# Will this change to a Trainium2 kernel pass its check?

The kernel runs 3 model parts in a row (loftr, citri, dsdec) on the 8 cores of one Trainium2 chip. It is written with Tile and Bass and kept as a source tree under src/, which a build step joins into one file. The check builds it, runs it in the instruction-level simulator with the race detector on, and compares the outputs with a reference. The source before the change passes.

## The change

~~~diff
--- a/src/citri/conv.py
+++ b/src/citri/conv.py
@@ -1,13 +1,7 @@
 from src.citri.config import CONV_N, FIRST, OWN_IN, OWN_OUT, TAPS
 from src.common.ops import OP, spread
 BANKS = (0, 1, 7)
-def diagonals(k, n, b):
-    k.nc.vector.wait_ge(k.act, n.act)
-    k.nc.vector.wait_ge(k.pool, 2)
-    for j in range(TAPS):
-        k.nc.vector.tensor_scalar(k.a.diag[:, b, j, :], k.a.ident[:], k.a.vc2[:, j * 8 + b:j * 8 + b + 1], None, OP.mult).then_inc(k.dve, 1)
-    return n._replace(dve=n.dve + TAPS)
-def diagonals_on_pool(k, n, blocks, act):
+def diagonals(k, n, blocks, act):
     k.nc.gpsimd.wait_ge(k.act, act)
     for b in blocks:
         taps = k.a.vc2[:, 0:88].rearrange("p (j b) -> p j b", b=8)[:, :, b]
@@ -16,17 +10,15 @@
     return n._replace(pool=n.pool + len(blocks))
 def edges(k, n):
     nc, a = k.nc, k.a
-    nc.gpsimd.wait_ge(k.act, n.act)
-    nc.gpsimd.wait_ge(k.dve, n.dve)
+    for engine, sem, first, m, e in ((nc.vector, k.dve, 128, 5, 2), (nc.gpsimd, k.pool, 122, 6, 3)):
+        engine.wait_ge(k.act, n.act)
+        engine.wait_ge(k.dve, n.dve)
+        engine.tensor_scalar(a.y0c[:, :, first:first + m], a.y0c[:, :, first:first + m], a.edge[:, e:e + 1], None, OP.mult).then_inc(sem, 1)
     at = 0
     for first, m in (*OWN_IN, (150, 32)):
         nc.gpsimd.tensor_copy(a.y0o[:, :, at:at + m], a.y0c[:, :, first:first + m]).then_inc(k.pool, 1)
         at += m
-    nc.vector.wait_ge(k.act, n.act)
-    nc.vector.wait_ge(k.dve, n.dve)
-    for first, m, e in ((128, 5, 2), (122, 6, 3)):
-        nc.vector.tensor_scalar(a.y0c[:, :, first:first + m], a.y0c[:, :, first:first + m], a.edge[:, e:e + 1], None, OP.mult).then_inc(k.dve, 1)
-    return n._replace(dve=n.dve + 2, pool=n.pool + 3)
+    return n._replace(dve=n.dve + 1, pool=n.pool + 4)
 def run(k, n):
     nc, a = k.nc, k.a
     for b in range(8):
--- a/src/citri/load.py
+++ b/src/citri/load.py
@@ -1,5 +1,5 @@
 from src.common import consts, stream
-WUP, WDOWN, WSQ, WEX = 6, (10, 11, 14, 15), 12, 13
+WUP, WDOWN, WSQ, WEX = 4, (8, 9, 12, 13), 10, 11
 PIECES = ((0, 6), (6, 8), (8, 12), (12, 16))
 def second(k, start, counts):
     a, ins = k.a, k.ins
@@ -13,7 +13,8 @@
     consts.rows(k.nc.gpsimd, k.small[2], k.a.vr2b, [k.ins["citri_" + v] for v in ("g_a0", "b_a0", "b_up0", "b_down0", "b_sq0", "b_ex0", "ls0")])
 def taps(k, n):
     k.nc.tensor.wait_ge(k.small[1], 16)
-    return consts.turn(k, n, k.a.vr2, 88, 6, k.a.vc2[:, 0:88])
+    k.nc.tensor.wait_ge(k.act, n.act)
+    return consts.turn(k, n, k.a.vr2, 88, 0, k.a.vc2[:, 0:88])
 def columns(k, n):
     k.nc.tensor.wait_ge(k.small[2], 112)
     n = consts.turn(k, n, k.a.vr2b, 57, 2, k.a.vc2[:, 88:145])
--- a/src/citri/norm.py
+++ b/src/citri/norm.py
@@ -1,6 +1,6 @@
 from src.citri import conv
 from src.citri.config import VEC
-from src.common import norms
+from src.common import consts, norms
 def run(k, n, pe):
     nc, a = k.nc, k.a
     for i, (engine, copy, sem) in enumerate(((nc.scalar, nc.scalar.copy, k.act), (nc.vector, nc.vector.tensor_copy, k.dve), (nc.scalar, nc.scalar.copy, k.act))):
@@ -8,13 +8,16 @@
         for src, b, c, m in conv.parts(a, i):
             copy(a.ub[:, b, c], src).then_inc(sem, 1)
     n = n._replace(act=n.act + 4, dve=n.dve + 2)
+    consts.warm(k, 2, 8)
     nc.tensor.wait_ge(k.act, n.act)
     nc.tensor.wait_ge(k.dve, n.dve)
     n = norms.mean(k, n, a.ones10[:], 2, 128, [a.ub[:, b, :] for b in range(8)], a.mu2[:])
+    consts.warm(k, 6, 24)
     spans = (slice(0, 3), slice(3, 6), slice(6, 8))
     n = norms.center(k, n, [(src, a.c2[:, b, c], a.mu2[:, c], m) for i in range(3) for src, b, c, m in conv.parts(a, i)],
                      [(a.c2[:, s, :], a.c2q[:, s, :], 2 * i + 2) for i, s in enumerate(spans)])
     n = norms.deviation(k, n, a.ones10[:], 3, 128, [(a.c2q[:, b, :], n.act - 2 + b // 3) for b in range(8)], a.eps[:, 1:2], a.rs3[:])
+    consts.warm(k, 6, 18)
     g, s = VEC["g_a"], VEC["b_a"]
     return norms.scale(k, n, a.c2, a.rs3[:], a.h3, ((0, 1, 2, 3), (4, 5, 6, 7)), a.vc2[:, g:g + 8], a.vc2[:, s:s + 8])
 
--- a/src/common/arena.py
+++ b/src/common/arena.py
@@ -12,8 +12,8 @@
     return out, base
 CONST = [
     ("ident", [128, 128], BF), ("ones5", [128, 128], BF), ("ones10", [128, 128], BF), ("ones11", [128, 128], BF),
-    ("onesrow", [1, 512], BF), ("edge", [128, 4], F32), ("eps", [128, 2], F32), ("brow", [1, 4, 512], BF),
-    ("vr1", [36, 128], BF), ("vc1", [128, 36], F32), ("vr2", [88, 128], BF), ("vr2b", [57, 128], BF), ("vc2", [128, 145], F32),
+    ("e0", [128, 182], BF), ("edge", [128, 4], F32), ("eps", [128, 2], F32), ("brow", [128, 4, 512], BF),
+    ("vr1", [8, 128], BF), ("vr1b", [20, 128], BF), ("vc1", [128, 28], F32), ("vr2", [88, 128], BF), ("vr2b", [57, 128], BF), ("vc2", [128, 145], F32),
     ("vr3", [32, 128], BF), ("vc3", [128, 32], F32), ("turn", [64, 64], BF), ("gc", [6, 512], BF), ("cs", [64, 2], F32), ("csb", [64, 2], BF),
 ]
 ACT1 = [
--- a/src/common/consts.py
+++ b/src/common/consts.py
@@ -4,16 +4,23 @@
 from src.loftr.config import ROWS
 def fixed(k, n):
     nc, a = k.nc, k.a
-    for t, v in ((a.ones5[:], 1 / 512), (a.onesrow[:], 1.0), (a.eps[:, 0:1], 1e-5), (a.eps[:, 1:2], 1e-6), (a.ones10[:], 1 / 1024), (a.ones11[:], 1 / 2048)):
+    for t, v in ((a.ones5[:], 1 / 512), (a.brow[:], 0.0), (a.e0[:], 0.0)):
+        nc.vector.memset(t, v).then_inc(k.dve, 1)
+    nc.vector.wait_ge(k.dve, n.dve + 3)
+    for t, v in ((a.e0[0:1, :], 1.0), (a.eps[:, 0:1], 1e-5), (a.eps[:, 1:2], 1e-6)):
         nc.vector.memset(t, v).then_inc(k.dve, 1)
     nc.gpsimd.memset(a.ident[:], 0.0).then_inc(k.pool, 1)
     nc.gpsimd.wait_ge(k.pool, n.pool + 1)
     nc.gpsimd.affine_select(out=a.ident[:], in_=a.ident[:], compare_op=OP.not_equal, fill=1.0, base=0, pattern=[[-1, 128]], channel_multiplier=1).then_inc(k.pool, 1)
     return n._replace(dve=n.dve + 6, pool=n.pool + 2)
-def warm(k, count):
+def means(k, n):
+    for t, v in ((k.a.ones10[:], 1 / 1024), (k.a.ones11[:], 1 / 2048)):
+        k.nc.vector.memset(t, v).then_inc(k.dve, 1)
+    return n._replace(dve=n.dve + 2)
+def warm(k, bank, count):
     for i in range(count):
-        k.nc.tensor.matmul(k.a.f32(3)[:, 0:128], k.a.ones5[:], k.a.ones5[:], start=True, stop=True)
-def edges(k, pid):
+        k.nc.tensor.matmul(k.a.f32(bank)[:, 0:128], k.a.ones5[:], k.a.ones5[:], start=True, stop=True)
+def edges(k, engine, pid):
     table = np.ones((8, 128, 4), np.float32)
     own = np.zeros(256, np.float32)
     for first, count, before, after in ROWS:
@@ -22,7 +29,7 @@
     table[0, :, 2] = 0
     table[7, :, 3] = 0
     masks = k.nc.inline_tensor(table, name="masks")
-    k.nc.scalar.dma_start(out=k.a.edge[:], in_=masks[bass.ds(pid, 1), :, :].rearrange("o p f -> (o p) f")).then_inc(k.small[4], 16)
+    engine.dma_start(out=k.a.edge[:], in_=masks[bass.ds(pid, 1), :, :].rearrange("o p f -> (o p) f")).then_inc(k.small[4], 16)
 def rows(engine, sem, tile, vectors):
     at = 0
     for v in vectors:
--- a/src/common/kernel.py
+++ b/src/common/kernel.py
@@ -9,7 +9,7 @@
         self.a = Arena(tc.nc)
         self.pe, self.act, self.dve, self.pool = (tc.alloc_semaphore(f"at_{n}") for n in Counts._fields)
         self.ring = [tc.alloc_semaphore(f"ring{i}") for i in range(RING)]
-        self.small = [tc.alloc_semaphore(f"small{i}") for i in range(8)]
+        self.small = [tc.alloc_semaphore(f"small{i}") for i in range(11)]
         self.fin = [tc.alloc_semaphore(f"fin{i}") for i in range(9)]
         self.mark = [tc.alloc_semaphore(f"mark{i}") for i in range(8)]
 def close(k, n, fin):
--- a/src/dsdec/load.py
+++ b/src/dsdec/load.py
@@ -1,6 +1,6 @@
 from src.common import consts
 from src.common.ops import OP
-WQ, WKV, WUK, LAT, ROT, WGATE, WUV, WO, WUP, WDOWN = 16, 17, 18, 19, 22, 23, 24, 28, 29, 30
+WQ, WKV, WUK, LAT, ROT, WGATE, WUV, WO, WUP, WDOWN = 14, 15, 16, 17, 20, 21, 22, 26, 27, 28
 def vectors(k):
     a, ins, pool = k.a, k.ins, k.nc.gpsimd
     consts.rows(pool, k.small[3], a.vr3, [ins["dsdec_g_a"], ins["dsdec_g_m"]])
--- a/src/loftr/kv.py
+++ b/src/loftr/kv.py
@@ -1,41 +1,36 @@
-from src.common import stream
 from src.common.ops import AF, OP
 from src.loftr.config import TILES
-from src.loftr.load import WK, WV
-def project(k, n):
+KEYS, VALUES = (2, 3), (6, 7)
+def project(k, n, t, h):
     nc, a = k.nc, k.a
-    nc.tensor.wait_ge(k.dve, 2)
-    for i, (w, load, row, bank) in enumerate(((a.wk, WK, 0, 2), (a.wv, WV, 1, 4))):
-        for t, (first, m) in enumerate(TILES):
-            out = a.f32(bank + t)[:m, :]
-            nc.tensor.matmul(out, a.onesrow[0:1, 0:m], a.brow[0:1, row, :], start=True, stop=False)
-            if i == t == 0:
-                nc.tensor.wait_ge(k.act, n.act)
-                nc.tensor.wait_ge(k.dve, n.dve)
-            if t == 0:
-                stream.wait(nc.tensor, k, load)
-            for b in range(4):
-                ins = nc.tensor.matmul(out, a.hT[:, b, first:first + m], w[:, b, :], start=False, stop=b == 3)
-            ins.then_inc(k.pe, 1)
-    return n._replace(pe=n.pe + 4)
-def activate(k, n):
+    first, m = TILES[t]
+    for i, (w, sem, bank) in enumerate(((a.wk, k.small[8], KEYS[t]), (a.wv, k.small[9], VALUES[t]))):
+        out = a.f32(bank)[:m, :]
+        nc.tensor.wait_ge(sem, 32)
+        nc.tensor.matmul(out, a.e0[:, 0:m], a.brow[:, i, :], start=True, stop=False)
+        for b in range(4):
+            if i == 0:
+                nc.tensor.wait_ge(*((k.act, h.act - (5, 1)[t] + b) if b < 2 else (k.dve, h.dve - (4, 1)[t] + b - 2)))
+            ins = nc.tensor.matmul(out, a.hT[:, b, first:first + m], w[:, b, :], start=False, stop=b == 3)
+        ins.then_inc(k.pe, 1)
+    return n._replace(pe=n.pe + 2)
+def activate(k, n, pe):
     nc, a = k.nc, k.a
     nc.vector.wait_ge(k.small[4], 16)
     nc.scalar.wait_ge(k.small[4], 16)
     for t, (first, m) in enumerate(TILES):
         nc.vector.tensor_copy(a.vv[:m, t, :, 64:65], a.edge[:m, t:t + 1].unsqueeze(1).broadcast_to([m, 4, 1])).then_inc(k.dve, 1)
     for t, (first, m) in enumerate(TILES):
-        nc.vector.wait_ge(k.pe, n.pe - 3 + t)
-        nc.vector.tensor_scalar(a.neg[:m, t, :], a.f32(2 + t)[:m, :], 0.0, None, OP.min).then_inc(k.dve, 1)
-    for t, (first, m) in enumerate(TILES):
-        p = a.f32(2 + t)[:m, :]
-        nc.scalar.wait_ge(k.dve, n.dve + 3 + t)
+        p = a.f32(KEYS[t])[:m, :]
+        nc.vector.wait_ge(k.pe, pe[t] - 1)
+        nc.vector.tensor_scalar(a.neg[:m, t, :], p, 0.0, None, OP.min).then_inc(k.dve, 1)
+        nc.scalar.wait_ge(k.dve, n.dve + 2 * t + 3)
         nc.scalar.activation(out=a.ek[:m, t, :], in_=a.neg[:m, t, :], func=AF.Exp).then_inc(k.act, 1)
         nc.vector.wait_ge(k.act, n.act + 3 * t + 1)
         nc.vector.scalar_tensor_tensor(a.kk[:m, t, :], p, 0.0, a.ek[:m, t, :], OP.max, OP.add).then_inc(k.dve, 1)
-        v = a.f32(4 + t)[:m, :].rearrange("p (g c) -> p g c", g=4)
+        v = a.f32(VALUES[t])[:m, :].rearrange("p (g c) -> p g c", g=4)
         mask = a.edge[:m, t:t + 1]
-        nc.scalar.wait_ge(k.pe, n.pe - 1 + t)
+        nc.scalar.wait_ge(k.pe, pe[t])
         nc.scalar.activation(out=a.vv[:m, t, :, 0:64], in_=v[:, :, 0:64], func=AF.Copy, scale=mask).then_inc(k.act, 1)
         nc.scalar.activation(out=a.vv[:m, t, :, 65:129], in_=v[:, :, 64:128], func=AF.Copy, scale=mask).then_inc(k.act, 1)
     return n._replace(act=n.act + 6, dve=n.dve + 6)
--- a/src/loftr/load.py
+++ b/src/loftr/load.py
@@ -1,29 +1,31 @@
 import concourse.bass as bass
 from src.common import consts, stream
-WK, WV, WQ, WO, WMUP, WMDOWN = range(6)
-def weights(k, names):
+WQ, WO, WMUP, WMDOWN = range(4)
+def weights(k, *names):
     tiles = dict(w_k=k.a.wk, w_v=k.a.wv, w_q=k.a.wq, w_o=k.a.wo, w_mup=k.a.wmup, w_mdown=k.a.wmdown)
     return [(tiles[name][:], k.ins["loftr_" + name].rearrange("(b p) c -> p b c", p=128), ()) for name in names]
 def start(k):
-    a, ins = k.a, k.ins
-    x, pid = ins["loftr_x"], k.nc.scalar.partition_id()
+    a, ins, sp, act = k.a, k.ins, k.nc.sync, k.nc.scalar
+    x, pid = ins["loftr_x"], sp.partition_id()
+    def bias(engine, sem, i, name):
+        engine.dma_start(out=a.brow[0:1, i, :], in_=ins["loftr_" + name].rearrange("(o c) -> o c", o=1)).then_inc(sem, 16)
     for at, tile, first, n in ((pid * 116 + 90, 0, 0, 128), ((pid * 12 + 91) % 96, 1, 0, 5), (pid * 12, 1, 5, 17), (pid * 32 + 1024, 1, 22, 32)):
-        k.nc.scalar.dma_start(out=a.x[first:first + n, tile, :], in_=x[bass.ds(at, n), :]).then_inc(k.small[5 + tile], 16)
-    consts.edges(k, pid)
-    sp, sem = k.nc.sync, k.small[0]
-    def bias(i, name):
-        sp.dma_start(out=a.brow[0:1, i, :], in_=ins["loftr_" + name].rearrange("(o c) -> o c", o=1)).then_inc(sem, 16)
-    stream.run(k, WK, weights(k, ["w_k"]))
-    consts.rows(sp, sem, a.vr1, [ins["loftr_g_a"], ins["loftr_b_a"]])
-    bias(0, "b_k")
-    bias(1, "b_v")
-    stream.run(k, WV, weights(k, ["w_v"]))
-    bias(2, "b_q")
-    consts.rows(sp, sem, a.vr1[8:], [ins["loftr_" + v] for v in ("g_m", "b_m", "b_mup", "b_mdown")])
-    bias(3, "b_o")
-    stream.run(k, WQ, weights(k, ["w_q", "w_o", "w_mup", "w_mdown"]))
+        sp.dma_start(out=a.x[first:first + n, tile, :], in_=x[bass.ds(at, n), :]).then_inc(k.small[5 + tile], 16)
+    consts.edges(k, sp, pid)
+    consts.rows(act, k.small[0], a.vr1, [ins["loftr_g_a"], ins["loftr_b_a"]])
+    act.wait_ge(k.dve, 2)
+    for i, (sem, w, b) in enumerate(((k.small[8], "w_k", "b_k"), (k.small[9], "w_v", "b_v"))):
+        ((out, src, _),) = weights(k, w)
+        act.dma_start(out=out, in_=src).then_inc(sem, 16)
+        bias(act, sem, i, b)
+    act.preload_act_table_set("natural_log_exp_and_others")
+    sp.wait_ge(k.dve, 2)
+    bias(sp, k.small[7], 2, "b_q")
+    bias(sp, k.small[7], 3, "b_o")
+    stream.run(k, WQ, weights(k, "w_q"))
+    consts.rows(sp, k.small[7], a.vr1b, [ins["loftr_" + v] for v in ("g_m", "b_m", "b_mup", "b_mdown")])
+    stream.run(k, WO, weights(k, "w_o", "w_mup", "w_mdown"))
 def columns(k, n):
-    k.nc.tensor.wait_ge(k.small[0], 160)
-    k.nc.tensor.wait_ge(k.pool, 2)
-    return consts.turn(k, n, k.a.vr1, 28, 7, k.a.vc1[:, 0:28])
+    k.nc.tensor.wait_ge(k.small[7], 96)
+    return consts.turn(k, n, k.a.vr1b, 20, 4, k.a.vc1[:, 8:28])
 
--- a/src/loftr/mlp.py
+++ b/src/loftr/mlp.py
@@ -1,4 +1,4 @@
-from src.common import norms, stream
+from src.common import consts, norms, stream
 from src.common.ops import AF, OP
 from src.loftr.config import NP, VEC
 from src.loftr.load import WMDOWN, WMUP
@@ -10,12 +10,15 @@
     nc.scalar.wait_ge(k.pe, n.pe)
     nc.scalar.copy(a.x1b[:, 2:4, :], half[1]).then_inc(k.act, 1)
     n = n._replace(act=n.act + 1, dve=n.dve + 1)
+    consts.warm(k, 1, 6)
     nc.tensor.wait_ge(k.act, n.act)
     nc.tensor.wait_ge(k.dve, n.dve)
     n = norms.mean(k, n, a.ones5[:], 7, NP, [a.x1b[:, b, :] for b in range(4)], a.mu1[:])
+    consts.warm(k, 1, 16)
     n = norms.center(k, n, [(half[h], a.c1[:, 2 * h:2 * h + 2, :], a.mu1[:], 2) for h in range(2)],
                      [(a.c1[:, 2 * h:2 * h + 2, :], a.c1q[:, 2 * h:2 * h + 2, :], h + 1) for h in range(2)])
     n = norms.deviation(k, n, a.ones5[:], 0, NP, [(a.c1q[:, b, :], n.act - 1 + b // 2) for b in range(4)], a.eps[:, 0:1], a.rs2[:])
+    consts.warm(k, 1, 16)
     return norms.scale(k, n, a.c1, a.rs2[:], a.h2, ((0, 1), (2, 3)), a.vc1[:, VEC["g_m"]:VEC["g_m"] + 4], a.vc1[:, VEC["b_m"]:VEC["b_m"] + 4])
 def up(k, n):
     nc, a = k.nc, k.a
@@ -35,6 +38,7 @@
 def down(k, n):
     nc, a = k.nc, k.a
     stream.wait(nc.tensor, k, WMDOWN)
+    nc.scalar.preload_act_table_set("natural_log_exp_and_others")
     for o in range(4):
         at = (o % 2) * NP
         out = a.f32(5 + o // 2)[:, at:at + NP]
--- a/src/loftr/norm.py
+++ b/src/loftr/norm.py
@@ -1,33 +1,51 @@
+from src.common import consts
 from src.common.ops import AF, OP
-from src.loftr.config import NP, TILES, VEC
+from src.loftr.config import TILES, VEC
 def run(k, n):
     nc, a = k.nc, k.a
-    for t, (first, m) in enumerate(TILES):
+    g, s = VEC["g_a"], VEC["b_a"]
+    def stats(t, m):
+        at = n.dve + 3 * t
         nc.vector.wait_ge(k.small[5 + t], (16, 48)[t])
         nc.vector.bn_stats(out=a.st1[:m, t, :], in_=a.x[:m, t, :]).then_inc(k.dve, 1)
-        nc.vector.wait_ge(k.dve, n.dve + 2 * t + 1)
+        nc.vector.wait_ge(k.dve, at + 1)
         nc.vector.bn_aggr(out=a.mv1[:m, t, :], in_=a.st1[:m, t, :]).then_inc(k.dve, 1)
-    for t, (first, m) in enumerate(TILES):
-        nc.scalar.wait_ge(k.dve, n.dve + 2 * t + 2)
+        nc.scalar.wait_ge(k.dve, at + 2)
         nc.scalar.activation(out=a.rs1[:m, t:t + 1], in_=a.mv1[:m, t, 1:2], func=AF.Ln, bias=a.eps[:m, 0:1]).then_inc(k.act, 1)
-        nc.scalar.wait_ge(k.act, n.act + 2 * t + 1)
+        nc.scalar.wait_ge(k.act, n.act + 5 * t + 1)
         nc.scalar.activation(out=a.rs1[:m, t:t + 1], in_=a.rs1[:m, t:t + 1], func=AF.Exp, scale=-0.5).then_inc(k.act, 1)
-        nc.vector.wait_ge(k.act, n.act + 2 * t + 2)
+    def rows(t, m):
+        nc.vector.wait_ge(k.act, n.act + 5 * t + 2)
         nc.vector.tensor_scalar(a.xh[:m, t, :], a.x[:m, t, :], a.mv1[:m, t, 0:1], a.rs1[:m, t:t + 1], OP.subtract, OP.mult).then_inc(k.dve, 1)
-        nc.tensor.wait_ge(k.dve, n.dve + 5 + t)
+        nc.tensor.wait_ge(k.dve, n.dve + 5 * t + 3)
         for b in range(4):
-            at = (b % 2) * NP + first
-            ins = nc.tensor.transpose(a.bf(b // 2)[:, at:at + m], a.xh[:m, t, b * 128:b * 128 + 128], a.ident[:m, :m])
+            ins = nc.tensor.transpose(a.bf(4 * t + b // 2)[:, b % 2 * 128:b % 2 * 128 + m], a.xh[:m, t, b * 128:b * 128 + 128], a.ident[:m, :m])
         ins.then_inc(k.pe, 1)
-    g, s = VEC["g_a"], VEC["b_a"]
+    def blocks(t, first, m, half):
+        for b in (2 * half, 2 * half + 1):
+            src = a.bf(4 * t + half)[:, b % 2 * 128:b % 2 * 128 + m]
+            out, gain, bias = a.hT[:, b, first:first + m], a.vc1[:, g + b:g + b + 1], a.vc1[:, s + b:s + b + 1]
+            if half == 0:
+                nc.scalar.activation(out=out, in_=src, func=AF.Identity, scale=gain, bias=bias).then_inc(k.act, 1)
+            else:
+                nc.vector.tensor_scalar(out, src, gain, bias, OP.mult, OP.add).then_inc(k.dve, 1)
+    (f0, m0), (f1, m1) = TILES
+    stats(0, m0)
+    nc.tensor.wait_ge(k.small[0], 32)
+    nc.tensor.wait_ge(k.pool, 2)
+    consts.turn(k, n, a.vr1, 8, 7, a.vc1[:, 0:8])
+    rows(0, m0)
     nc.scalar.wait_ge(k.pe, n.pe + 2)
+    nc.scalar.wait_ge(k.act, n.act + 3)
+    blocks(0, f0, m0, 0)
+    stats(1, m1)
     nc.vector.wait_ge(k.pe, n.pe + 2)
-    nc.vector.wait_ge(k.act, n.act)
-    for b in range(4):
-        src = a.bf(b // 2)[:, (b % 2) * NP:(b % 2) * NP + NP]
-        if b < 2:
-            nc.scalar.activation(out=a.hT[:, b, :], in_=src, func=AF.Identity, scale=a.vc1[:, g + b:g + b + 1], bias=a.vc1[:, s + b:s + b + 1]).then_inc(k.act, 1)
-        else:
-            nc.vector.tensor_scalar(a.hT[:, b, :], src, a.vc1[:, g + b:g + b + 1], a.vc1[:, s + b:s + b + 1], OP.mult, OP.add).then_inc(k.dve, 1)
-    return n._replace(pe=n.pe + 2, act=n.act + 6, dve=n.dve + 8)
+    nc.vector.wait_ge(k.act, n.act + 3)
+    blocks(0, f0, m0, 1)
+    rows(1, m1)
+    nc.scalar.wait_ge(k.pe, n.pe + 3)
+    blocks(1, f1, m1, 0)
+    nc.vector.wait_ge(k.pe, n.pe + 3)
+    blocks(1, f1, m1, 1)
+    return n._replace(pe=n.pe + 3, act=n.act + 9, dve=n.dve + 10)
 
--- a/src/loftr/oproj.py
+++ b/src/loftr/oproj.py
@@ -10,7 +10,7 @@
         c = slice(b * 128, b * 128 + 128)
         for t, (first, m) in enumerate(TILES):
             add(b, a.x[:m, t, c], a.ident[:m, :m], start=b % 2 == 0 and t == 0, cols=slice(first, first + m))
-        add(b, a.brow[0:1, 3, c], a.onesrow[0:1, 0:NP])
+        add(b, a.brow[:, 3, c], a.e0[:])
     stream.wait(nc.tensor, k, WO)
     for h in range(2):
         nc.tensor.wait_ge(k.dve, n.dve - 1 + h)
--- a/src/loftr/query.py
+++ b/src/loftr/query.py
@@ -5,22 +5,23 @@
 def project(k, n):
     nc, a = k.nc, k.a
     stream.wait(nc.tensor, k, WQ)
+    nc.tensor.wait_ge(k.small[7], 96)
     for h in range(2):
         for b in (2 * h, 2 * h + 1):
-            out = a.f32(6 + h)[:, (b % 2) * NP:(b % 2) * NP + NP]
-            nc.tensor.matmul(out, a.brow[0:1, 2, b * 128:b * 128 + 128], a.onesrow[0:1, 0:NP], start=True, stop=False)
+            out = a.f32(4 + h)[:, (b % 2) * NP:(b % 2) * NP + NP]
+            nc.tensor.matmul(out, a.brow[:, 2, b * 128:b * 128 + 128], a.e0[:], start=True, stop=False)
             for i in range(4):
                 ins = nc.tensor.matmul(out, a.wq[:, i, b * 128:b * 128 + 128], a.hT[:, i, :], start=False, stop=i == 3)
         ins.then_inc(k.pe, 1)
     for h in range(2):
         nc.vector.wait_ge(k.pe, n.pe + h + 1)
-        nc.vector.tensor_scalar(a.neg[:, h, 0:2 * NP], a.f32(6 + h)[:, 0:2 * NP], 0.0, None, OP.min).then_inc(k.dve, 1)
+        nc.vector.tensor_scalar(a.neg[:, h, 0:2 * NP], a.f32(4 + h)[:, 0:2 * NP], 0.0, None, OP.min).then_inc(k.dve, 1)
     for h in range(2):
         ek = a.ek[:, h, 0:2 * NP]
         nc.scalar.wait_ge(k.dve, n.dve + h + 1)
         nc.scalar.activation(out=ek, in_=a.neg[:, h, 0:2 * NP], func=AF.Exp).then_inc(k.act, 1)
         nc.vector.wait_ge(k.act, n.act + h + 1)
-        nc.vector.scalar_tensor_tensor(a.qT[:, 2 * h:2 * h + 2, :].rearrange("p b c -> p (b c)"), a.f32(6 + h)[:, 0:2 * NP], 0.0, ek, OP.max, OP.add).then_inc(k.dve, 1)
+        nc.vector.scalar_tensor_tensor(a.qT[:, 2 * h:2 * h + 2, :].rearrange("p b c -> p (b c)"), a.f32(4 + h)[:, 0:2 * NP], 0.0, ek, OP.max, OP.add).then_inc(k.dve, 1)
     return n._replace(pe=n.pe + 2, act=n.act + 2, dve=n.dve + 4)
 def mix(k, n):
     nc, a = k.nc, k.a
--- a/src/schedule.py
+++ b/src/schedule.py
@@ -15,36 +15,34 @@
     done |= {(k.mark[m], value): k.a.pick(name, "") for m, value, name in ready}
     return k.tc.tile_critical(name=f"section{i}", done=done)
 def first(k):
-    with section(k, 0, "01234567", "ident ones5 ones10 ones11 onesrow eps edge x vr1 brow vc1 xh st1 mv1 rs1 hT neg ek kk vv qT sn sd wk wv wq wo wmup wmdown "
+    with section(k, 0, "01234567", "ident ones5 ones10 ones11 e0 eps edge x vr1 vr1b brow vc1 xh st1 mv1 rs1 hT neg ek kk vv qT sn sd wk wv wq wo wmup wmdown "
                  "vr2 vr2b vc2 gl diag vr3 gc csb", (0, 4, "ssend")):
         load.start(k)
-        k.nc.scalar.preload_act_table_set("natural_log_exp_and_others")
         n = consts.fixed(k, START)
         k.nc.tensor.wait_ge(k.dve, 1)
-        consts.warm(k, 36)
+        consts.warm(k, 3, 60)
         load2.vectors(k)
         load3.vectors(k)
-        n = load.columns(k, n)
+        n = h = norm.run(k, n)
+        n = t0 = kv.project(k, n, 0, h)
         n = taps = load2.taps(k, n)
-        n = norm.run(k, n)
-        n = kv.project(k, n)
-        n = conv.diagonals(k, n, 1)
-        n = kv.activate(k, n)
+        n = t1 = kv.project(k, n, 1, h)
+        n = kv.activate(k, n, (t0.pe, t1.pe))
         n = kv.state(k, n, k.mark[0])
         n = query.project(k, n)
         n = load2.columns(k, n)
-        n = conv.diagonals(k, n, 2)
+        n = load.columns(k, n)
+        n = consts.means(k, n)
         n = state.blank(k, n)
-        n = conv.diagonals_on_pool(k, n, (0,), taps.act)
-        k.nc.tensor.wait_ge(k.dve, n.dve - 11)
-        consts.warm(k, 24)
+        n = conv.diagonals(k, n, (0, 1), taps.act)
+        consts.warm(k, 3, 24)
         close(k, n, k.fin[0])
     return n
 def second(k, n):
-    with section(k, 1, "01234567", "ident onesrow eps edge sall sn sd qT neg mixT x brow wo x1b mu1 c1 c1q rs2 h2 vc1 vc2 diag wmup hid1 wmdown wup wdown wsq wex y0c y0o ones5 "
+    with section(k, 1, "01234567", "ident e0 ones5 eps edge sall sn sd qT neg mixT x brow wo x1b mu1 c1 c1q rs2 h2 vc1 vc2 diag wmup hid1 wmdown wup wdown wsq wex y0c y0o "
                  "vr3 vc3 csb cs turn"):
         n = load3.columns(k, n)
-        n = conv.diagonals_on_pool(k, n, (3, 4, 5, 6), 0)
+        n = conv.diagonals(k, n, range(2, 8), 0)
         n = t = state.total(k, n)
         n = query.mix(k, n)
         q = n
@@ -52,14 +50,13 @@
         n = mlp.norm(k, n)
         n = u = mlp.up(k, n)
         n = load3.turn(k, n)
-        n = conv.diagonals(k, n, 7)
         n = mlp.down(k, n)
         stream.run(k, load2.WUP, load2.second(k, t.pe, (q.pe, o.pe, u.pe, n.pe)))
         n = conv.edges(k, n)
         close(k, n, k.fin[1])
     return n
 def third(k, n):
-    with section(k, 2, "01234567", "ident eps diag y0c y0o y0r ub mu2 ones10 c2 c2q rs3 h3 vc2 wup hid2 wdown yT ysum ysb wsq wq3 wkv wuk wukT lat latT qs qpad",
+    with section(k, 2, "01234567", "ident eps diag y0c y0o y0r ub mu2 ones10 c2 c2q rs3 h3 vc2 wup hid2 wdown yT ysum ysb wsq wq3 wkv wuk wukT lat latT qs qpad ones5",
                  (1, 3, "e2s")):
         n = c = conv.run(k, n)
         n = t = out.turn(k, n)
~~~

## Review

The diff alone is known so far. It has consts.turn use bank 7 for vr1 (as before), bank 4 for the new vr1b and bank 0 for vr2, discards the counts returned by the call in loftr/norm.py, adds consts.warm on banks 1, 2 and 6, and raises the count of the first warm call on bank 3. Question, from those hunks: what does consts.turn wait for, which engine copies its result out of PSUM, and which counts does it raise?

~~~text
$ cat -n src/common/consts.py | sed -n '1,60p'
1	import concourse.bass as bass
2	import numpy as np
3	from src.common.ops import AF, OP
4	from src.loftr.config import ROWS
5	def fixed(k, n):
6	    nc, a = k.nc, k.a
7	    for t, v in ((a.ones5[:], 1 / 512), (a.onesrow[:], 1.0), (a.eps[:, 0:1], 1e-5), (a.eps[:, 1:2], 1e-6), (a.ones10[:], 1 / 1024), (a.ones11[:], 1 / 2048)):
8	        nc.vector.memset(t, v).then_inc(k.dve, 1)
9	    nc.gpsimd.memset(a.ident[:], 0.0).then_inc(k.pool, 1)
10	    nc.gpsimd.wait_ge(k.pool, n.pool + 1)
11	    nc.gpsimd.affine_select(out=a.ident[:], in_=a.ident[:], compare_op=OP.not_equal, fill=1.0, base=0, pattern=[[-1, 128]], channel_multiplier=1).then_inc(k.pool, 1)
12	    return n._replace(dve=n.dve + 6, pool=n.pool + 2)
13	def warm(k, count):
14	    for i in range(count):
15	        k.nc.tensor.matmul(k.a.f32(3)[:, 0:128], k.a.ones5[:], k.a.ones5[:], start=True, stop=True)
16	def edges(k, pid):
17	    table = np.ones((8, 128, 4), np.float32)
18	    own = np.zeros(256, np.float32)
19	    for first, count, before, after in ROWS:
20	        own[first + before:first + count - after] = 1
21	    table[:, :, 0], table[:, :, 1] = own[:128], own[128:]
22	    table[0, :, 2] = 0
23	    table[7, :, 3] = 0
24	    masks = k.nc.inline_tensor(table, name="masks")
25	    k.nc.scalar.dma_start(out=k.a.edge[:], in_=masks[bass.ds(pid, 1), :, :].rearrange("o p f -> (o p) f")).then_inc(k.small[4], 16)
26	def rows(engine, sem, tile, vectors):
27	    at = 0
28	    for v in vectors:
29	        flat = v.rearrange("(r c) -> r c", c=128) if len(v.shape) == 1 else v.rearrange("j (b c) -> (j b) c", c=128)
30	        engine.dma_start(out=tile[at:at + flat.shape[0], :], in_=flat).then_inc(sem, 16)
31	        at += flat.shape[0]
32	def turn(k, n, rows, count, bank, out):
33	    nc, a = k.nc, k.a
34	    nc.tensor.transpose(a.bf(bank)[:, 0:count], rows[0:count, :], a.ident[0:count, 0:count]).then_inc(k.pe, 1)
35	    nc.scalar.wait_ge(k.pe, n.pe + 1)
36	    nc.scalar.activation(out=out, in_=a.bf(bank)[:, 0:count], func=AF.Copy).then_inc(k.act, 1)
37	    return n._replace(pe=n.pe + 1, act=n.act + 1)
~~~

The lines answer: turn (32-37) has the tensor engine transpose into the bank with no wait of its own, then the scalar engine waits on pe, copies out and raises act. Hazards: bank 4 (vr1b) after query.project reads banks 4 and 5; bank 0 (vr2) after norm; bank 7 (vr1) before values; conv counts after pool moves; ones5 and ones10 liveness; small[7] sharing. Question, from the taps hunk: what do taps and columns wait for?

~~~text
$ cat -n src/citri/load.py | sed -n '1,40p'
1	from src.common import consts, stream
2	WUP, WDOWN, WSQ, WEX = 6, (10, 11, 14, 15), 12, 13
3	PIECES = ((0, 6), (6, 8), (8, 12), (12, 16))
4	def second(k, start, counts):
5	    a, ins = k.a, k.ins
6	    up, down = (ins[f"citri_w_{v}0"].rearrange("(b p) c -> p b c", p=128) for v in ("up", "down"))
7	    ups = [(a.wup[:, 2 * i:2 * i + 2, :], up[:, 2 * i:2 * i + 2, :], ((k.pe, start),)) for i in range(4)]
8	    downs = [(a.wdown[:, lo:hi, :], down[:, lo:hi, :], ((k.pe, at),)) for (lo, hi), at in zip(PIECES, counts)]
9	    squeeze = [(a.wsq[:], ins["citri_w_sq0"].rearrange("(b p) c -> p b c", p=128), ()), (a.wex[:], ins["citri_w_ex0"][:, :], ())]
10	    return ups + downs[:2] + squeeze + downs[2:]
11	def vectors(k):
12	    consts.rows(k.nc.gpsimd, k.small[1], k.a.vr2, [k.ins["citri_taps0"]])
13	    consts.rows(k.nc.gpsimd, k.small[2], k.a.vr2b, [k.ins["citri_" + v] for v in ("g_a0", "b_a0", "b_up0", "b_down0", "b_sq0", "b_ex0", "ls0")])
14	def taps(k, n):
15	    k.nc.tensor.wait_ge(k.small[1], 16)
16	    return consts.turn(k, n, k.a.vr2, 88, 6, k.a.vc2[:, 0:88])
17	def columns(k, n):
18	    k.nc.tensor.wait_ge(k.small[2], 112)
19	    n = consts.turn(k, n, k.a.vr2b, 57, 2, k.a.vc2[:, 88:145])
20	    k.nc.scalar.wait_ge(k.act, n.act)
21	    k.nc.scalar.mul(k.a.gl[:, 0, :], k.a.vc2[:, 137:145], 0.5).then_inc(k.act, 1)
22	    return n._replace(act=n.act + 1)
~~~

The lines show taps waits on small[1] plus the added act wait, and columns (17-22) puts only a small[2] wait on the tensor engine before turn into bank 2; neither waits on dve. Hazard raised: turn of vr1b into bank 4 after query.project, whose hunk has the vector engine read banks 4 and 5. Question: does src/loftr/query.py put any later tensor wait on those vector reads inside project?

~~~text
$ cat -n src/loftr/query.py | sed -n '1,60p'
1	from src.common import stream
2	from src.common.ops import AF, OP
3	from src.loftr.config import NP
4	from src.loftr.load import WQ
5	def project(k, n):
6	    nc, a = k.nc, k.a
7	    stream.wait(nc.tensor, k, WQ)
8	    for h in range(2):
9	        for b in (2 * h, 2 * h + 1):
10	            out = a.f32(6 + h)[:, (b % 2) * NP:(b % 2) * NP + NP]
11	            nc.tensor.matmul(out, a.brow[0:1, 2, b * 128:b * 128 + 128], a.onesrow[0:1, 0:NP], start=True, stop=False)
12	            for i in range(4):
13	                ins = nc.tensor.matmul(out, a.wq[:, i, b * 128:b * 128 + 128], a.hT[:, i, :], start=False, stop=i == 3)
14	        ins.then_inc(k.pe, 1)
15	    for h in range(2):
16	        nc.vector.wait_ge(k.pe, n.pe + h + 1)
17	        nc.vector.tensor_scalar(a.neg[:, h, 0:2 * NP], a.f32(6 + h)[:, 0:2 * NP], 0.0, None, OP.min).then_inc(k.dve, 1)
18	    for h in range(2):
19	        ek = a.ek[:, h, 0:2 * NP]
20	        nc.scalar.wait_ge(k.dve, n.dve + h + 1)
21	        nc.scalar.activation(out=ek, in_=a.neg[:, h, 0:2 * NP], func=AF.Exp).then_inc(k.act, 1)
22	        nc.vector.wait_ge(k.act, n.act + h + 1)
23	        nc.vector.scalar_tensor_tensor(a.qT[:, 2 * h:2 * h + 2, :].rearrange("p b c -> p (b c)"), a.f32(6 + h)[:, 0:2 * NP], 0.0, ek, OP.max, OP.add).then_inc(k.dve, 1)
24	    return n._replace(pe=n.pe + 2, act=n.act + 2, dve=n.dve + 4)
25	def mix(k, n):
26	    nc, a = k.nc, k.a
27	    for h in range(2):
28	        for i, (w, bank) in enumerate(((a.sd, 3), (a.sn, 1))):
29	            if h == 0:
30	                nc.tensor.wait_ge(k.act, n.act - 1 + i)
31	                nc.tensor.wait_ge(k.dve, n.dve - 1 + i)
32	            for g in (2 * h, 2 * h + 1):
33	                ins = nc.tensor.matmul(a.f32(bank + h)[:, (g % 2) * NP:(g % 2) * NP + NP], w[:, g, :], a.qT[:, g, :], start=True, stop=True)
34	            ins.then_inc(k.pe, 1)
35	        den = a.neg[:, h, 0:2 * NP]
36	        nc.scalar.wait_ge(k.pe, n.pe + 2 * h + 1)
37	        nc.scalar.activation(out=den, in_=a.f32(3 + h)[:, 0:2 * NP], func=AF.Ln, bias=a.eps[:, 1:2]).then_inc(k.act, 1)
38	        nc.scalar.wait_ge(k.act, n.act + 2 * h + 1)
39	        nc.scalar.activation(out=den, in_=den, func=AF.Exp, scale=-1.0).then_inc(k.act, 1)
40	        nc.vector.wait_ge(k.pe, n.pe + 2 * h + 2)
41	        nc.vector.wait_ge(k.act, n.act + 2 * h + 2)
42	        nc.vector.tensor_tensor(a.mixT[:, 2 * h:2 * h + 2, :].rearrange("p b c -> p (b c)"), a.f32(1 + h)[:, 0:2 * NP], den, OP.mult).then_inc(k.dve, 1)
43	    return n._replace(pe=n.pe + 4, act=n.act + 4, dve=n.dve + 2)
~~~

The lines of src/citri/load.py gave no dve wait for the tensor engine. From the schedule hunk, query.project is followed by load2.columns and then load.columns, and the section is opened by section(). Question: what does section() release, and what stands between those calls?

~~~text
$ cat -n src/schedule.py | sed -n '1,80p'
1	from src.citri import conv, ffn, gate
2	from src.citri import load as load2
3	from src.citri import norm as norm2
4	from src.citri import out as out2
5	from src.common import consts, exchange, softmax, stream
6	from src.common.kernel import CLOSERS, START, close
7	from src.dsdec import attend, cache, final, latent
8	from src.dsdec import ffn as ffn3
9	from src.dsdec import load as load3
10	from src.dsdec import query as query3
11	from src.dsdec.config import SCALE
12	from src.loftr import kv, load, mlp, norm, oproj, out, query, state
13	def section(k, i, banks, names, *ready):
14	    done = {(k.fin[i], CLOSERS): k.a.pick(names, banks)}
15	    done |= {(k.mark[m], value): k.a.pick(name, "") for m, value, name in ready}
16	    return k.tc.tile_critical(name=f"section{i}", done=done)
17	def first(k):
18	    with section(k, 0, "01234567", "ident ones5 ones10 ones11 onesrow eps edge x vr1 brow vc1 xh st1 mv1 rs1 hT neg ek kk vv qT sn sd wk wv wq wo wmup wmdown "
19	                 "vr2 vr2b vc2 gl diag vr3 gc csb", (0, 4, "ssend")):
20	        load.start(k)
21	        k.nc.scalar.preload_act_table_set("natural_log_exp_and_others")
22	        n = consts.fixed(k, START)
23	        k.nc.tensor.wait_ge(k.dve, 1)
24	        consts.warm(k, 36)
25	        load2.vectors(k)
26	        load3.vectors(k)
27	        n = load.columns(k, n)
28	        n = taps = load2.taps(k, n)
29	        n = norm.run(k, n)
30	        n = kv.project(k, n)
31	        n = conv.diagonals(k, n, 1)
32	        n = kv.activate(k, n)
33	        n = kv.state(k, n, k.mark[0])
34	        n = query.project(k, n)
35	        n = load2.columns(k, n)
36	        n = conv.diagonals(k, n, 2)
37	        n = state.blank(k, n)
38	        n = conv.diagonals_on_pool(k, n, (0,), taps.act)
39	        k.nc.tensor.wait_ge(k.dve, n.dve - 11)
40	        consts.warm(k, 24)
41	        close(k, n, k.fin[0])
42	    return n
43	def second(k, n):
44	    with section(k, 1, "01234567", "ident onesrow eps edge sall sn sd qT neg mixT x brow wo x1b mu1 c1 c1q rs2 h2 vc1 vc2 diag wmup hid1 wmdown wup wdown wsq wex y0c y0o ones5 "
45	                 "vr3 vc3 csb cs turn"):
46	        n = load3.columns(k, n)
47	        n = conv.diagonals_on_pool(k, n, (3, 4, 5, 6), 0)
48	        n = t = state.total(k, n)
49	        n = query.mix(k, n)
50	        q = n
51	        n = o = oproj.run(k, n)
52	        n = mlp.norm(k, n)
53	        n = u = mlp.up(k, n)
54	        n = load3.turn(k, n)
55	        n = conv.diagonals(k, n, 7)
56	        n = mlp.down(k, n)
57	        stream.run(k, load2.WUP, load2.second(k, t.pe, (q.pe, o.pe, u.pe, n.pe)))
58	        n = conv.edges(k, n)
59	        close(k, n, k.fin[1])
60	    return n
61	def third(k, n):
62	    with section(k, 2, "01234567", "ident eps diag y0c y0o y0r ub mu2 ones10 c2 c2q rs3 h3 vc2 wup hid2 wdown yT ysum ysb wsq wq3 wkv wuk wukT lat latT qs qpad",
63	                 (1, 3, "e2s")):
64	        n = c = conv.run(k, n)
65	        n = t = out.turn(k, n)
66	        n = norm2.run(k, n, c.pe)
67	        n = load3.blank(k, n)
68	        n = ffn.up(k, n)
69	        stream.run(k, load3.WQ, load3.early(k))
70	        n = out.copy(k, n, t.pe)
71	        n = ffn.down(k, n)
72	        n = gate.squeeze(k, n, k.mark[1])
73	        n = cache.keys(k, n)
74	        n = cache.latents(k, n, 0, ((3, 5, 7), (4, 6, 1)), ((k.act, n.act), (k.dve, n.dve)))
75	        close(k, n, k.fin[2])
76	    return n
77	def fourth(k, n):
78	    with section(k, 3, "01234567", "ident eps e2r sq sqb vc2 gl wex x3f x3 yT y0o y1T y1r x3q xg vc3 r3 r3c ones10 wq3 wkv qn qr turn wukT lat rot latT rotT wgate wupg",
79	                 (2, 1, "kvs"), (3, 2, "qs")):
80	        n = e = gate.excite(k, n)
~~~

The earlier lines of src/citri/load.py show bank 2 reused by columns with no dve wait. From the diff, kv.activate reads keys in banks 2 and 3 and values in banks 6 and 7, and kv.state follows it. Question: in src/loftr/kv.py, which waits does state put on the tensor engine, and which banks does it write?

~~~text
$ cat -n src/loftr/kv.py | sed -n '1,75p'
1	from src.common import stream
2	from src.common.ops import AF, OP
3	from src.loftr.config import TILES
4	from src.loftr.load import WK, WV
5	def project(k, n):
6	    nc, a = k.nc, k.a
7	    nc.tensor.wait_ge(k.dve, 2)
8	    for i, (w, load, row, bank) in enumerate(((a.wk, WK, 0, 2), (a.wv, WV, 1, 4))):
9	        for t, (first, m) in enumerate(TILES):
10	            out = a.f32(bank + t)[:m, :]
11	            nc.tensor.matmul(out, a.onesrow[0:1, 0:m], a.brow[0:1, row, :], start=True, stop=False)
12	            if i == t == 0:
13	                nc.tensor.wait_ge(k.act, n.act)
14	                nc.tensor.wait_ge(k.dve, n.dve)
15	            if t == 0:
16	                stream.wait(nc.tensor, k, load)
17	            for b in range(4):
18	                ins = nc.tensor.matmul(out, a.hT[:, b, first:first + m], w[:, b, :], start=False, stop=b == 3)
19	            ins.then_inc(k.pe, 1)
20	    return n._replace(pe=n.pe + 4)
21	def activate(k, n):
22	    nc, a = k.nc, k.a
23	    nc.vector.wait_ge(k.small[4], 16)
24	    nc.scalar.wait_ge(k.small[4], 16)
25	    for t, (first, m) in enumerate(TILES):
26	        nc.vector.tensor_copy(a.vv[:m, t, :, 64:65], a.edge[:m, t:t + 1].unsqueeze(1).broadcast_to([m, 4, 1])).then_inc(k.dve, 1)
27	    for t, (first, m) in enumerate(TILES):
28	        nc.vector.wait_ge(k.pe, n.pe - 3 + t)
29	        nc.vector.tensor_scalar(a.neg[:m, t, :], a.f32(2 + t)[:m, :], 0.0, None, OP.min).then_inc(k.dve, 1)
30	    for t, (first, m) in enumerate(TILES):
31	        p = a.f32(2 + t)[:m, :]
32	        nc.scalar.wait_ge(k.dve, n.dve + 3 + t)
33	        nc.scalar.activation(out=a.ek[:m, t, :], in_=a.neg[:m, t, :], func=AF.Exp).then_inc(k.act, 1)
34	        nc.vector.wait_ge(k.act, n.act + 3 * t + 1)
35	        nc.vector.scalar_tensor_tensor(a.kk[:m, t, :], p, 0.0, a.ek[:m, t, :], OP.max, OP.add).then_inc(k.dve, 1)
36	        v = a.f32(4 + t)[:m, :].rearrange("p (g c) -> p g c", g=4)
37	        mask = a.edge[:m, t:t + 1]
38	        nc.scalar.wait_ge(k.pe, n.pe - 1 + t)
39	        nc.scalar.activation(out=a.vv[:m, t, :, 0:64], in_=v[:, :, 0:64], func=AF.Copy, scale=mask).then_inc(k.act, 1)
40	        nc.scalar.activation(out=a.vv[:m, t, :, 65:129], in_=v[:, :, 64:128], func=AF.Copy, scale=mask).then_inc(k.act, 1)
41	    return n._replace(act=n.act + 6, dve=n.dve + 6)
42	def state(k, n, mark):
43	    nc, a = k.nc, k.a
44	    nc.tensor.wait_ge(k.dve, n.dve)
45	    nc.tensor.wait_ge(k.act, n.act)
46	    for h in range(2):
47	        for g in (2 * h, 2 * h + 1):
48	            out = a.f32(h)[:, (g % 2) * 129:(g % 2) * 129 + 129]
49	            for t, (first, m) in enumerate(TILES):
50	                ins = nc.tensor.matmul(out, a.kk[:m, t, g * 128:g * 128 + 128], a.vv[:m, t, g, :], start=t == 0, stop=t == 1)
51	        ins.then_inc(k.pe, 1)
52	        p = a.f32(h)[:, 0:258].rearrange("p (g c) -> p g c", g=2)
53	        nc.scalar.wait_ge(k.pe, n.pe + h + 1)
54	        nc.scalar.activation(out=a.ssend[0:64, 2 * h:2 * h + 2, :], in_=p[0:64, :, 0:65], func=AF.Copy).then_inc(mark, 1)
55	        nc.vector.wait_ge(k.pe, n.pe + h + 1)
56	        nc.vector.tensor_copy(a.ssend[64:128, 2 * h:2 * h + 2, :], p[64:128, :, 64:129]).then_inc(mark, 1)
57	    return n._replace(pe=n.pe + 2)
~~~

The lines show state (44-45) waits on dve and act before its tensor work, so turn into bank 2 follows the keys' readers; project in query.py (15-24) puts no tensor wait after its vector reads. Bank 4 looks open. Question, from the enlarged small list: which lines use each small semaphore, including small[7]?

~~~text
$ grep -rnE 'small\[|small,|\.warm\(|consts\.turn' src
src/citri/load.py:12:    consts.rows(k.nc.gpsimd, k.small[1], k.a.vr2, [k.ins["citri_taps0"]])
src/citri/load.py:13:    consts.rows(k.nc.gpsimd, k.small[2], k.a.vr2b, [k.ins["citri_" + v] for v in ("g_a0", "b_a0", "b_up0", "b_down0", "b_sq0", "b_ex0", "ls0")])
src/citri/load.py:15:    k.nc.tensor.wait_ge(k.small[1], 16)
src/citri/load.py:16:    return consts.turn(k, n, k.a.vr2, 88, 6, k.a.vc2[:, 0:88])
src/citri/load.py:18:    k.nc.tensor.wait_ge(k.small[2], 112)
src/citri/load.py:19:    n = consts.turn(k, n, k.a.vr2b, 57, 2, k.a.vc2[:, 88:145])
src/schedule.py:24:        consts.warm(k, 36)
src/schedule.py:40:        consts.warm(k, 24)
src/schedule.py:100:        n = latent.run(k, n, k.small[7])
src/schedule.py:116:        n = attend.context(k, n, k.small[7])
src/common/consts.py:25:    k.nc.scalar.dma_start(out=k.a.edge[:], in_=masks[bass.ds(pid, 1), :, :].rearrange("o p f -> (o p) f")).then_inc(k.small[4], 16)
src/loftr/norm.py:6:        nc.vector.wait_ge(k.small[5 + t], (16, 48)[t])
src/loftr/kv.py:23:    nc.vector.wait_ge(k.small[4], 16)
src/loftr/kv.py:24:    nc.scalar.wait_ge(k.small[4], 16)
src/loftr/load.py:11:        k.nc.scalar.dma_start(out=a.x[first:first + n, tile, :], in_=x[bass.ds(at, n), :]).then_inc(k.small[5 + tile], 16)
src/loftr/load.py:13:    sp, sem = k.nc.sync, k.small[0]
src/loftr/load.py:26:    k.nc.tensor.wait_ge(k.small[0], 160)
src/loftr/load.py:28:    return consts.turn(k, n, k.a.vr1, 28, 7, k.a.vc1[:, 0:28])
src/dsdec/load.py:6:    consts.rows(pool, k.small[3], a.vr3, [ins["dsdec_g_a"], ins["dsdec_g_m"]])
src/dsdec/load.py:7:    pool.dma_start(out=a.gc[:], in_=ins["dsdec_g_c"].rearrange("(o c) -> o c", o=1).broadcast_to([6, 512])).then_inc(k.small[3], 16)
src/dsdec/load.py:10:            pool.dma_start(out=a.csb[32 * h:32 * h + 32, i:i + 1], in_=ins[name].rearrange("o c -> c o")).then_inc(k.small[3], 16)
src/dsdec/load.py:12:    k.nc.tensor.wait_ge(k.small[3], 112)
src/dsdec/load.py:13:    return consts.turn(k, n, k.a.vr3, 32, 7, k.a.vc3[:])
src/dsdec/load.py:20:    nc.vector.wait_ge(k.small[3], 112)
~~~

The lines of kv.py answered the bank 2 question: state's dve and act waits cover it. Still open is whether bank 4 named by f32 and by bf is the same memory, and where the resized brow, e0 and vr1b lie. Question, from the arena hunk: does the layout still fit?

~~~text
$ cat -n src/common/arena.py | sed -n '1,79p'
1	from src.common.ops import BF, F32
2	BASE, END = 16640, 229344
3	BANKS = 8
4	def lay(base, *items):
5	    out = {}
6	    for name, shape, dtype in items:
7	        size = 4 if dtype == F32 else 2
8	        for n in shape[1:]:
9	            size *= n
10	        out[name] = (base, shape, dtype)
11	        base += -(-size // 32) * 32
12	    return out, base
13	CONST = [
14	    ("ident", [128, 128], BF), ("ones5", [128, 128], BF), ("ones10", [128, 128], BF), ("ones11", [128, 128], BF),
15	    ("onesrow", [1, 512], BF), ("edge", [128, 4], F32), ("eps", [128, 2], F32), ("brow", [1, 4, 512], BF),
16	    ("vr1", [36, 128], BF), ("vc1", [128, 36], F32), ("vr2", [88, 128], BF), ("vr2b", [57, 128], BF), ("vc2", [128, 145], F32),
17	    ("vr3", [32, 128], BF), ("vc3", [128, 32], F32), ("turn", [64, 64], BF), ("gc", [6, 512], BF), ("cs", [64, 2], F32), ("csb", [64, 2], BF),
18	]
19	ACT1 = [
20	    ("x", [128, 2, 512], BF), ("xh", [128, 2, 512], BF), ("st1", [128, 2, 6], F32), ("mv1", [128, 2, 2], F32), ("rs1", [128, 2], F32),
21	    ("hT", [128, 4, 182], BF), ("neg", [128, 2, 512], F32), ("ek", [128, 2, 512], BF), ("kk", [128, 2, 512], BF), ("vv", [128, 2, 4, 129], BF),
22	    ("ssend", [128, 4, 65], BF), ("sall", [128, 8, 260], BF), ("sn", [128, 4, 128], BF), ("sd", [128, 4, 128], BF),
23	    ("qT", [128, 4, 182], BF), ("mixT", [128, 4, 182], BF), ("x1b", [128, 4, 182], BF), ("c1", [128, 4, 182], BF), ("c1q", [128, 4, 182], BF),
24	    ("mu1", [128, 182], F32), ("rs2", [128, 182], F32), ("h2", [128, 4, 182], BF), ("hid1", [128, 8, 182], BF),
25	]
26	KEEP = [("y0c", [128, 4, 182], BF), ("y0o", [128, 4, 160], BF), ("y0r", [128, 2, 512], BF)]
27	ACT2 = [
28	    ("ub", [128, 8, 128], BF), ("c2", [128, 8, 128], BF), ("c2q", [128, 8, 128], BF), ("mu2", [128, 128], F32), ("rs3", [128, 128], F32), ("h3", [128, 8, 128], BF),
29	    ("hid2", [128, 16, 128], BF), ("yT", [128, 8, 128], BF), ("ysum", [128, 8], F32), ("ysb", [128, 8], BF),
30	    ("e2s", [128, 73], BF), ("e2r", [128, 8, 73], BF), ("sq", [128, 4], F32), ("sqb", [128, 1], BF), ("gl", [128, 3, 8], F32),
31	    ("y1T", [128, 8, 128], BF), ("y1r", [128, 1024], BF),
32	]
33	ACT3 = [
34	    ("x3f", [128, 8, 48], F32), ("x3", [128, 8, 48], BF), ("x3q", [128, 8, 48], BF), ("xg", [128, 16, 48], BF), ("r3", [128, 48], F32), ("r3c", [48, 1], F32),
35	    ("qn", [128, 2, 48], BF), ("qr", [64, 2, 48], BF), ("qs", [128, 8, 10, 6], BF), ("qall", [128, 8, 10, 6], BF), ("qpad", [128, 5, 6, 32], BF),
36	    ("kvs", [48, 72], BF), ("kvall", [6, 8, 72], BF), ("latn", [6, 576], BF), ("lsq", [6, 4], F32), ("lat0", [1, 6, 512], BF), ("krt", [64, 6], BF),
37	    ("P", [96, 2, 513], BF), ("smx", [96, 2, 8], F32), ("PT", [128, 2, 5, 96], BF), ("ctxT", [128, 4, 96], BF),
38	    ("y2T", [128, 16, 48], BF), ("y2r", [48, 2048], BF), ("rotT", [64, 6, 513], BF),
39	]
40	ACT3B = [
41	    ("mixs", [128, 16, 6], BF), ("mixall", [128, 8, 96], BF), ("os", [128, 2, 48], BF), ("oall", [128, 8, 96], BF),
42	    ("xn", [128, 16, 48], F32), ("xnq", [128, 16, 48], BF), ("xg2", [128, 16, 48], BF), ("r4", [128, 48], F32),
43	    ("gt", [128, 3, 48], F32), ("tt", [128, 3, 48], F32), ("ut", [128, 3, 48], F32), ("hid3", [128, 3, 48], BF), ("fs", [128, 96], BF),
44	]
45	W1 = [("wk", [128, 4, 512], BF), ("wv", [128, 4, 512], BF), ("wq", [128, 4, 512], BF), ("wo", [128, 4, 512], BF),
46	      ("wmup", [128, 4, 1024], BF), ("wmdown", [128, 8, 512], BF)]
47	W1B = [("wdown", [128, 16, 1024], BF)]
48	W1C = [("wgate", [128, 16, 384], BF), ("wupg", [128, 16, 384], BF)]
49	W2 = [("wup", [128, 8, 2048], BF)]
50	W2B = [("wuv", [128, 4, 2048], BF), ("wo3", [128, 16, 256], BF), ("hidall", [128, 8, 144], BF), ("fall", [128, 8, 96], BF)]
51	DIAG = [("diag", [128, 8, 11, 128], BF)]
52	DIAGB = [("latT", [128, 6, 4, 513], BF)]
53	OWN = [("wq3", [128, 16, 384], BF), ("wsq", [128, 8, 128], BF), ("wex", [128, 1024], BF), ("lat", [128, 6, 4, 512], BF), ("rot", [128, 6, 4, 64], BF),
54	       ("wkv", [128, 16, 72], BF), ("wuk", [128, 4, 2, 128], BF), ("wukT", [128, 2, 512], BF)]
55	LATE = [("wdown3", [128, 24, 256], BF)]
56	def plan():
57	    spots, marks = {}, {}
58	    def put(mark, base, items, room=None):
59	        got, end = lay(base, *items)
60	        assert room is None or end <= base + room, (mark, end - base, room)
61	        spots.update(got)
62	        marks[mark] = end
63	        return end
64	    a = put("const", BASE, CONST)
65	    b = max(put("act1", a, ACT1), put("act3", a, ACT3))
66	    c = put("keep", b, KEEP)
67	    d = put("act2", c, ACT2)
68	    put("act3b", c, ACT3B, 12832)
69	    e = put("w1", d, W1)
70	    put("w1b", d, W1B, e - d)
71	    put("w1c", d, W1C, e - d)
72	    f = put("w2", e, W2)
73	    put("w2b", e, W2B, f - e)
74	    g = max(put("diag", f, DIAG), put("diagb", f, DIAGB))
75	    put("own", g, OWN)
76	    put("late", g, LATE, 12288)
77	    return spots, marks
78	class Arena:
79	    def __init__(self, nc):
~~~

The lines of schedule.py showed section() and the call order. From the conv hunk, diag blocks move to the gpsimd queue and edges splits between vector and gpsimd. Question, in src/citri/conv.py: which counts does run wait for on the tensor engine before diag and y0c are read?

~~~text
$ cat -n src/citri/conv.py | sed -n '1,70p'
1	from src.citri.config import CONV_N, FIRST, OWN_IN, OWN_OUT, TAPS
2	from src.common.ops import OP, spread
3	BANKS = (0, 1, 7)
4	def diagonals(k, n, b):
5	    k.nc.vector.wait_ge(k.act, n.act)
6	    k.nc.vector.wait_ge(k.pool, 2)
7	    for j in range(TAPS):
8	        k.nc.vector.tensor_scalar(k.a.diag[:, b, j, :], k.a.ident[:], k.a.vc2[:, j * 8 + b:j * 8 + b + 1], None, OP.mult).then_inc(k.dve, 1)
9	    return n._replace(dve=n.dve + TAPS)
10	def diagonals_on_pool(k, n, blocks, act):
11	    k.nc.gpsimd.wait_ge(k.act, act)
12	    for b in blocks:
13	        taps = k.a.vc2[:, 0:88].rearrange("p (j b) -> p j b", b=8)[:, :, b]
14	        k.nc.gpsimd.affine_select(out=k.a.diag[:, b], in_=spread(taps, 2, 128), compare_op=OP.is_equal, fill=0.0, base=0,
15	                                  pattern=[[0, TAPS], [-1, 128]], channel_multiplier=1).then_inc(k.pool, 1)
16	    return n._replace(pool=n.pool + len(blocks))
17	def edges(k, n):
18	    nc, a = k.nc, k.a
19	    nc.gpsimd.wait_ge(k.act, n.act)
20	    nc.gpsimd.wait_ge(k.dve, n.dve)
21	    at = 0
22	    for first, m in (*OWN_IN, (150, 32)):
23	        nc.gpsimd.tensor_copy(a.y0o[:, :, at:at + m], a.y0c[:, :, first:first + m]).then_inc(k.pool, 1)
24	        at += m
25	    nc.vector.wait_ge(k.act, n.act)
26	    nc.vector.wait_ge(k.dve, n.dve)
27	    for first, m, e in ((128, 5, 2), (122, 6, 3)):
28	        nc.vector.tensor_scalar(a.y0c[:, :, first:first + m], a.y0c[:, :, first:first + m], a.edge[:, e:e + 1], None, OP.mult).then_inc(k.dve, 1)
29	    return n._replace(dve=n.dve + 2, pool=n.pool + 3)
30	def run(k, n):
31	    nc, a = k.nc, k.a
32	    for b in range(8):
33	        out = a.f32(BANKS[b // 3])[:, (b % 3) * CONV_N:(b % 3 + 1) * CONV_N]
34	        for j in range(TAPS):
35	            ins = nc.tensor.matmul(out, a.diag[:, b, j, :], a.y0c[:, b % 4, FIRST + j:FIRST + j + CONV_N], start=j == 0, stop=j == TAPS - 1)
36	        if b in (2, 5, 7):
37	            ins.then_inc(k.pe, 1)
38	    return n._replace(pe=n.pe + 3)
39	def parts(a, i):
40	    out, at, m = [], 0, (3, 3, 2)[i]
41	    bank = a.f32(BANKS[i])[:, 0:m * CONV_N].rearrange("p (b c) -> p b c", b=m)
42	    for first, n in OWN_OUT:
43	        out.append((bank[:, :, first:first + n], slice(3 * i, 3 * i + m), slice(at, at + n), m))
44	        at += n
45	    return out
~~~

The grep shows small[7] is also handed to latent.run and attend.context at schedule.py 100 and 116, so the 96 added by the diff may meet later waits; arena and conv lines show fit and no waits in conv.run. Question, from schedule.py 100 and 116: does anything clear the semaphore passed there?

~~~text
$ grep -rnE '\bsem\b|sem_clear|clear\(|def close|CLOSERS|def (bf|f32|pick)' src
src/citri/norm.py:6:    for i, (engine, copy, sem) in enumerate(((nc.scalar, nc.scalar.copy, k.act), (nc.vector, nc.vector.tensor_copy, k.dve), (nc.scalar, nc.scalar.copy, k.act))):
src/citri/norm.py:9:            copy(a.ub[:, b, c], src).then_inc(sem, 1)
src/schedule.py:6:from src.common.kernel import CLOSERS, START, close
src/schedule.py:14:    done = {(k.fin[i], CLOSERS): k.a.pick(names, banks)}
src/common/arena.py:86:    def pick(self, names, banks):
src/common/arena.py:88:    def f32(self, i):
src/common/arena.py:90:    def bf(self, i):
src/common/stream.py:7:        for sem, value in credits:
src/common/stream.py:8:            sp.wait_ge(sem, value)
src/common/consts.py:26:def rows(engine, sem, tile, vectors):
src/common/consts.py:30:        engine.dma_start(out=tile[at:at + flat.shape[0], :], in_=flat).then_inc(sem, 16)
src/common/kernel.py:15:def close(k, n, fin):
src/common/kernel.py:17:    for engine, sem, count in ((nc.tensor, k.pe, n.pe), (nc.scalar, k.act, n.act), (nc.vector, k.dve, n.dve), (nc.gpsimd, k.pool, n.pool)):
src/common/kernel.py:18:        engine.wait_ge(sem, count)
src/common/kernel.py:20:CLOSERS = 4
src/loftr/load.py:13:    sp, sem = k.nc.sync, k.small[0]
src/loftr/load.py:15:        sp.dma_start(out=a.brow[0:1, i, :], in_=ins["loftr_" + name].rearrange("(o c) -> o c", o=1)).then_inc(sem, 16)
src/loftr/load.py:17:    consts.rows(sp, sem, a.vr1, [ins["loftr_g_a"], ins["loftr_b_a"]])
src/loftr/load.py:22:    consts.rows(sp, sem, a.vr1[8:], [ins["loftr_" + v] for v in ("g_m", "b_m", "b_mup", "b_mdown")])
src/dsdec/final.py:20:    for h, (engine, copy, sem) in enumerate(((nc.scalar, nc.scalar.copy, k.act), (nc.vector, nc.vector.tensor_copy, k.dve))):
src/dsdec/final.py:22:        copy(a.y2r[:, h * 1024:h * 1024 + 1024], a.bf(h)[0:48, :]).then_inc(sem, 1)
src/dsdec/cache.py:15:    for sem, value in free:
src/dsdec/cache.py:16:        nc.tensor.wait_ge(sem, value)
src/dsdec/cache.py:28:            engine, copy, sem = ((nc.scalar, nc.scalar.copy, k.act), (nc.vector, nc.vector.tensor_copy, k.dve))[h]
src/dsdec/cache.py:32:                copy(a.latT[:, b, 2 * h:2 * h + 2, at:at + 256], src[:, :, s * 256:s * 256 + 256]).then_inc(sem, 1)
src/dsdec/attend.py:6:    for h, (copy, sem) in enumerate(((k.nc.vector.tensor_copy, k.dve), (k.nc.scalar.copy, k.act))):
src/dsdec/attend.py:8:        copy(k.a.qpad[:].rearrange("p c b (r h) -> p h c b r", h=2)[:, h, :, :, 0:8], src).then_inc(sem, 1)
src/dsdec/attend.py:31:    engine, copy, sem = ((nc.vector, nc.vector.tensor_copy, k.dve), (nc.scalar, nc.scalar.copy, k.act))[t]
src/dsdec/attend.py:33:    copy(a.PT[:, t, 0:4, :].rearrange("p j c -> p (j c)"), bank[:, 0:384]).then_inc(sem, 1)
src/dsdec/attend.py:34:    copy(a.PT[0:1, t, 4, :], bank[0:1, 384:480]).then_inc(sem, 1)
src/dsdec/attend.py:50:    for h, (engine, copy, sem) in enumerate(((nc.scalar, nc.scalar.copy, k.act), (nc.vector, nc.vector.tensor_copy, k.dve))):
src/dsdec/attend.py:52:        copy(a.ctxT[:, 2 * h:2 * h + 2, :].rearrange("p c n -> p (c n)"), a.f32(h)[:, 0:192]).then_inc(sem, 1)
~~~

Arena lines to 79 gave the layout but not f32, bf or pick, so the bank question is still unanswered. From that result, the Arena class continues from line 78. Question: do bf(4) and f32(4) name the same PSUM bank bytes, which decides whether the vr1b turn meets the vector reads of query.project?

~~~text
$ cat -n src/common/arena.py | sed -n '78,120p'
78	class Arena:
79	    def __init__(self, nc):
80	        spots, marks = plan()
81	        0 and print({k: v - BASE for k, v in marks.items()}, "room", END - BASE)
82	        self.slab = nc.alloc_sbuf_tensor("slab", [128, (END - BASE) // 2 - 64], BF)
83	        for name, (offset, shape, dtype) in spots.items():
84	            setattr(self, name, nc.alloc_sbuf_tensor_at(name, shape, dtype, offset=offset))
85	        self.bank = [nc.alloc_psum_tensor(f"bank{i}", [128, 512], F32) for i in range(BANKS)]
86	    def pick(self, names, banks):
87	        return [getattr(self, n)[:] for n in names.split()] + [self.bank[int(b)][:] for b in banks]
88	    def f32(self, i):
89	        return self.bank[i][:]
90	    def bf(self, i):
91	        return self.bank[i][:].bitcast(BF)
~~~

The grep for sem did not show the parameter of latent.run or attend.context, and arena lines 88-91 show f32(4) and bf(4) are one bank. From schedule.py 100 and 116, the small[7] sharing stays open. Question: which lines under src/dsdec wait on or raise the semaphore passed there, and with what values?

~~~text
$ grep -rnE 'def run\(k, n|def context|def |dma_start|then_inc\((ready|mark|got|dma|done|small|late|s),|wait_ge\((?!k\.(pe|act|dve|pool))|, 16\)' src/dsdec
src/dsdec/latent.py:3:def run(k, n, sent):
src/dsdec/latent.py:14:    nc.scalar.dma_start(out=a.lat0[:], in_=a.latn[:, 0:512]).then_inc(sent, 16)
src/dsdec/query.py:5:def norm(k, n):
src/dsdec/query.py:26:def project(k, n, mark):
src/dsdec/query.py:47:    nc.scalar.activation(out=a.kvs[:], in_=kv, func=AF.Copy, scale=a.r3c[:, 0:1]).then_inc(mark, 1)
src/dsdec/query.py:49:def absorb(k, n, mark):
src/dsdec/query.py:61:    nc.scalar.copy(qs[:, 0:8], a.f32(7)[:, 0:384].rearrange("p (i s b) -> p i s b", i=8, s=8)).then_inc(mark, 1)
src/dsdec/query.py:63:    nc.vector.tensor_copy(qs[0:64, 8:10], a.f32(0)[0:64, 0:96].rearrange("p (i s b) -> p i s b", i=2, s=8)).then_inc(mark, 1)
src/dsdec/query.py:65:def scatter(k):
src/dsdec/final.py:3:def blank(k, n):
src/dsdec/final.py:6:def send(k):
src/dsdec/final.py:8:def total(k, n):
src/dsdec/ffn.py:5:def gather_mix(k):
src/dsdec/ffn.py:7:def oproj(k, n, mark):
src/dsdec/ffn.py:15:    nc.vector.tensor_copy(a.os[:].rearrange("p i t -> p (i t)"), a.f32(4)[:, 0:96]).then_inc(mark, 1)
src/dsdec/ffn.py:17:def gather_o(k):
src/dsdec/ffn.py:19:def norm(k, n):
src/dsdec/ffn.py:22:    half = (slice(0, 8), slice(8, 16))
src/dsdec/ffn.py:42:def gate(k, n, mark):
src/dsdec/ffn.py:61:    nc.vector.scalar_tensor_tensor(a.hid3[:], a.tt[:], 0.5, a.ut[:], OP.mult, OP.mult).then_inc(mark, 1)
src/dsdec/ffn.py:63:def gather_hidden(k):
src/dsdec/ffn.py:65:def down(k, n, mark):
src/dsdec/ffn.py:77:    nc.vector.tensor_copy(a.fs[:], a.f32(4)[:, 0:96]).then_inc(mark, 1)
src/dsdec/cache.py:3:def keys(k, n):
src/dsdec/cache.py:13:def latents(k, n, first, banks, free):
src/dsdec/cache.py:34:def rotary(k, n, banks):
src/dsdec/attend.py:5:def pack(k, n):
src/dsdec/attend.py:10:def spans(k, t):
src/dsdec/attend.py:12:def scores(k, n, t, s):
src/dsdec/attend.py:22:def weights(k, n, t, dve):
src/dsdec/attend.py:24:def turn(k, n, t, dve):
src/dsdec/attend.py:36:def context(k, n, new):
src/dsdec/attend.py:38:    nc.tensor.wait_ge(new, 16)
src/dsdec/attend.py:54:def mix(k, n, mark):
src/dsdec/attend.py:65:    nc.vector.tensor_copy(a.mixs[:].rearrange("p h b -> p (h b)"), a.f32(2)[:, 0:96]).then_inc(mark, 1)
src/dsdec/load.py:4:def vectors(k):
src/dsdec/load.py:7:    pool.dma_start(out=a.gc[:], in_=ins["dsdec_g_c"].rearrange("(o c) -> o c", o=1).broadcast_to([6, 512])).then_inc(k.small[3], 16)
src/dsdec/load.py:10:            pool.dma_start(out=a.csb[32 * h:32 * h + 32, i:i + 1], in_=ins[name].rearrange("o c -> c o")).then_inc(k.small[3], 16)
src/dsdec/load.py:11:def columns(k, n):
src/dsdec/load.py:14:def turn(k, n):
(48 lines in all)
~~~

The grep shows attend.py 38 waits for 16 on the semaphore passed in, and latent.py 14 has the scalar queue add 16 with the lat0 copy, so 96 already present meets that wait. Bank 4 remains the earlier hazard. Question, from those two hazards: which races does the library name?

~~~text
$ grep -rnE '[Ss]emaphore race|[Dd]ata race|race_detect|RaceDetector|class .*Race|happens.before' lib/concourse
(library or docs, not printed)
~~~

The grep named race_detector.pyi with RaceCondition, SemaphoreRace and PsumBankConflict, but those lines did not show how accesses or waits are compared. Bank 4 is decided by lines read; the small[7] reuse likely fires later. The warm banks in mlp.norm and citri norm, and the e0 and ones5 readers past section 0, stayed partly unread. Question: which finding does the check print first?

## Verdict

1. The change moves query.project from banks 6 and 7 to 4 and 5, and moves load.columns after it, with its turn in bank 4 instead of 7.
2. Before, load.columns ran ahead of query.project in section 0 (schedule.py 27), and after query.project that section used turn in load2.columns alone, in bank 2 (citri/load.py 19). State's dve and act waits (kv.py 44-45) order bank 2 and the old key readers.
3. Now the vector engine reads f32(4) in query.project twice, the second time after the scalar Exp (query.py 15-23). The tensor engine goes on with small[2] at 112 (citri/load.py 18), turn into bank 2, small[7] at 96, then turn into bank 4. Turn (consts.py 32-37) gives the tensor engine no wait, and f32(4) and bf(4) are one bank (arena.py 88-91). Columns 0 to 19 in BF overlap the vector reads, with no ordering: this should fire.
4. Banks 0 and 7 close: taps now waits on n.act, and kv.project waits on hT counts in the diff before the values of tile 1.
5. Sharing small[7]: attend.py 38 waits for 16, latent.py 14 adds 16, and 96 is already there, so that wait guards nothing. This hazard is real but later, in another section.
6. Layout shrinks in CONST, so memory is closed. The warm banks of later sections remain open. The bank 4 overlap weighs most: data race.

Forecast: data race.

## The check

~~~text
tile_stack_loftr_citri_dsdec.py: 34 modules, 1348 lines
E   concourse.bass_interp.WorkerRaceCondition: Worker process crashed during simulation: 1 (exit code 1), 2 (exit code 1), 3 (exit code 1), 4 (exit code 1), 5 (exit code 1), 6 (exit code 1), 7 (exit code 1), 8 (exit code 1)
E   Worker 1 raised bass_rust.PsumBankConflict: PSUM bank conflict (core 0): PE WRITE(bank4) and the earlier DVE READ(bank4) both use PSUM bank 4, partitions 0-31, and nothing orders them: the earlier instruction is DVE instruction #25 and engine PE is only synchronized with DVE instructions through #22. Two engines may not access one 2048-byte PSUM bank within the same 32-partition quadrant at the same time, reads included and whether or not their bytes overlap (here partitions 0-127 on DVE and 0-127 on PE): the bank is one single-ported RAM per partition and the hardware does not arbitrate. On trn2 the NEFF runs to completion and NRT reports TRAINIUM_NC_ERROR_TYPE_PSUM_COLLISION (NRT_EXEC_COMPLETED_WITH_ERR, code 1004), a colliding read can return corrupted data and a colliding Activation or DVE write is mostly dropped; measured for every pairing of a PE write, an Activation read or write and a DVE read or write in one block, clean across quadrants and across banks. Order the two with a semaphore wait, or put them on different banks. (neuron-cc's scheduler fences such pairs, in a p
E   Prior Instruction I-484 : DVE TensorScalarPtr wait:S[at_pe]>=11 out=[dt.float32@timed_kernel/neg_120_set:[[1024, 128], [1, 364]]] in=[dt.float32@bank4_set:[[512, 128], [1, 364]], 0] op0=AluOpType.min reverse0=False op1=AluOpType.bypass reverse1=False apply_transpose=False is_tensor_scalar_addr=False is_scalar_tensor_tensor=False is_tensor_tensor_scan=False negate_second_output=False  update:S[at_dve]++1 layer=timed_kernel
E   Current Instruction I-502 :  PE Matmult wait:S[small7]>=96 out=[dt.bfloat16@bank4_set:[[1024, 128], [1, 20]]] in=[dt.bfloat16@timed_kernel/ident_94_set:[[128, 20], [1, 20]], dt.bfloat16@timed_kernel/vr1b_103_set:[[128, 20], [1, 128]]] start_tensor_calc=True stop_tensor_calc=True is_transpose=True tile_size=(32, 128) tile_position=(0, 0)  update:S[at_pe]++1 layer=timed_kernel
E   Prior READ AP: PhysicalAccessPattern(ap=[[512, 128], [1, 364]], offset=0, dtype=dt.float32, dynamic_ap_info=None, memref='bank4', memsetref='bank4_set', shape_register=None, bass_ap=None)
E   Current WRITE AP: PhysicalAccessPattern(ap=[[1024, 128], [1, 20]], offset=0, dtype=dt.bfloat16, dynamic_ap_info=None, memref='bank4', memsetref='bank4_set', shape_register=None, bass_ap=None)
E   Prior Instruction Traceback:
E     File "test_sim_stack_loftr_citri_dsdec.py", line 1161, in test_tile_stack_loftr_citri_dsdec
E       _rtest()
E     File "test_sim_stack_loftr_citri_dsdec.py", line 867, in test_tile_stack_loftr_citri_dsdec
E       _ret = tile_stack_loftr_citri_dsdec_kernel(tc, ins, outs)
E     File "src/main.py:8, in tile_stack_loftr_citri_dsdec_kernel
E       schedule__run(common_kernel__Kernel(tc, ins, outs))
E     File "src/schedule.py:118, in schedule__run
E       n = schedule__first(k)
E     File "src/schedule.py:32, in schedule__first
E       n = loftr_query__project(k, n)
E     File "src/loftr/query.py:18, in loftr_query__project
E       nc.vector.tensor_scalar(a.neg[:, h, 0:2 * loftr_config__NP], a.f32(4 + h)[:, 0:2 * loftr_config__NP], 0.0, None, common_ops__OP.min).then_inc(k.dve, 1)
E   Current Instruction Traceback:
E     File "test_sim_stack_loftr_citri_dsdec.py", line 1161, in test_tile_stack_loftr_citri_dsdec
E       _rtest()
E     File "test_sim_stack_loftr_citri_dsdec.py", line 867, in test_tile_stack_loftr_citri_dsdec
E       _ret = tile_stack_loftr_citri_dsdec_kernel(tc, ins, outs)
E     File "src/main.py:8, in tile_stack_loftr_citri_dsdec_kernel
E       schedule__run(common_kernel__Kernel(tc, ins, outs))
E     File "src/schedule.py:118, in schedule__run
E       n = schedule__first(k)
E     File "src/schedule.py:34, in schedule__first
E       n = loftr_load__columns(k, n)
E     File "src/loftr/load.py:30, in loftr_load__columns
E       return common_consts__turn(k, n, k.a.vr1b, 20, 4, k.a.vc1[:, 8:28])
E     File "src/common/consts.py:41, in common_consts__turn
E       nc.tensor.transpose(a.bf(bank)[:, 0:count], rows[0:count, :], a.ident[0:count, 0:count]).then_inc(k.pe, 1)
E   (The other workers' errors are in this exception's `raised`, and on stderr.)
1 failed
~~~

## Finding the cause

The check printed a PsumBankConflict on bank 4: the vr1b transpose in load.columns against query.project's vector read, PE synchronized only through DVE #22 of #25. That is the overlap in the verdict. The small[7] sharing was not reached. Question, from the same message: what does src/loftr/load.py now hold around line 30, and who raises small[7]?

~~~text
$ cat -n src/loftr/load.py | sed -n '1,31p'
1	import concourse.bass as bass
2	from src.common import consts, stream
3	WQ, WO, WMUP, WMDOWN = range(4)
4	def weights(k, *names):
5	    tiles = dict(w_k=k.a.wk, w_v=k.a.wv, w_q=k.a.wq, w_o=k.a.wo, w_mup=k.a.wmup, w_mdown=k.a.wmdown)
6	    return [(tiles[name][:], k.ins["loftr_" + name].rearrange("(b p) c -> p b c", p=128), ()) for name in names]
7	def start(k):
8	    a, ins, sp, act = k.a, k.ins, k.nc.sync, k.nc.scalar
9	    x, pid = ins["loftr_x"], sp.partition_id()
10	    def bias(engine, sem, i, name):
11	        engine.dma_start(out=a.brow[0:1, i, :], in_=ins["loftr_" + name].rearrange("(o c) -> o c", o=1)).then_inc(sem, 16)
12	    for at, tile, first, n in ((pid * 116 + 90, 0, 0, 128), ((pid * 12 + 91) % 96, 1, 0, 5), (pid * 12, 1, 5, 17), (pid * 32 + 1024, 1, 22, 32)):
13	        sp.dma_start(out=a.x[first:first + n, tile, :], in_=x[bass.ds(at, n), :]).then_inc(k.small[5 + tile], 16)
14	    consts.edges(k, sp, pid)
15	    consts.rows(act, k.small[0], a.vr1, [ins["loftr_g_a"], ins["loftr_b_a"]])
16	    act.wait_ge(k.dve, 2)
17	    for i, (sem, w, b) in enumerate(((k.small[8], "w_k", "b_k"), (k.small[9], "w_v", "b_v"))):
18	        ((out, src, _),) = weights(k, w)
19	        act.dma_start(out=out, in_=src).then_inc(sem, 16)
20	        bias(act, sem, i, b)
21	    act.preload_act_table_set("natural_log_exp_and_others")
22	    sp.wait_ge(k.dve, 2)
23	    bias(sp, k.small[7], 2, "b_q")
24	    bias(sp, k.small[7], 3, "b_o")
25	    stream.run(k, WQ, weights(k, "w_q"))
26	    consts.rows(sp, k.small[7], a.vr1b, [ins["loftr_" + v] for v in ("g_m", "b_m", "b_mup", "b_mdown")])
27	    stream.run(k, WO, weights(k, "w_o", "w_mup", "w_mdown"))
28	def columns(k, n):
29	    k.nc.tensor.wait_ge(k.small[7], 96)
30	    return consts.turn(k, n, k.a.vr1b, 20, 4, k.a.vc1[:, 8:28])
~~~

The message names bank 4 and the turn call. A replacement bank must have every earlier reader ordered before the tensor engine reaches load.columns. Question, from that need: which lines of src/loftr name a bank by number, so that a bank last read before state's waits (kv.py) can be chosen?

~~~text
$ grep -rnE 'f32\(|bf\(|KEYS|VALUES|turn\(|warm\(|def ' src/loftr
src/loftr/norm.py:4:def run(k, n):
src/loftr/norm.py:7:    def stats(t, m):
src/loftr/norm.py:17:    def rows(t, m):
src/loftr/norm.py:22:            ins = nc.tensor.transpose(a.bf(4 * t + b // 2)[:, b % 2 * 128:b % 2 * 128 + m], a.xh[:m, t, b * 128:b * 128 + 128], a.ident[:m, :m])
src/loftr/norm.py:24:    def blocks(t, first, m, half):
src/loftr/norm.py:26:            src = a.bf(4 * t + half)[:, b % 2 * 128:b % 2 * 128 + m]
src/loftr/norm.py:36:    consts.turn(k, n, a.vr1, 8, 7, a.vc1[:, 0:8])
src/loftr/query.py:5:def project(k, n):
src/loftr/query.py:11:            out = a.f32(4 + h)[:, (b % 2) * NP:(b % 2) * NP + NP]
src/loftr/query.py:18:        nc.vector.tensor_scalar(a.neg[:, h, 0:2 * NP], a.f32(4 + h)[:, 0:2 * NP], 0.0, None, OP.min).then_inc(k.dve, 1)
src/loftr/query.py:24:        nc.vector.scalar_tensor_tensor(a.qT[:, 2 * h:2 * h + 2, :].rearrange("p b c -> p (b c)"), a.f32(4 + h)[:, 0:2 * NP], 0.0, ek, OP.max, OP.add).then_inc(k.dve, 1)
src/loftr/query.py:26:def mix(k, n):
src/loftr/query.py:34:                ins = nc.tensor.matmul(a.f32(bank + h)[:, (g % 2) * NP:(g % 2) * NP + NP], w[:, g, :], a.qT[:, g, :], start=True, stop=True)
src/loftr/query.py:38:        nc.scalar.activation(out=den, in_=a.f32(3 + h)[:, 0:2 * NP], func=AF.Ln, bias=a.eps[:, 1:2]).then_inc(k.act, 1)
src/loftr/query.py:43:        nc.vector.tensor_tensor(a.mixT[:, 2 * h:2 * h + 2, :].rearrange("p b c -> p (b c)"), a.f32(1 + h)[:, 0:2 * NP], den, OP.mult).then_inc(k.dve, 1)
src/loftr/kv.py:3:KEYS, VALUES = (2, 3), (6, 7)
src/loftr/kv.py:4:def project(k, n, t, h):
src/loftr/kv.py:7:    for i, (w, sem, bank) in enumerate(((a.wk, k.small[8], KEYS[t]), (a.wv, k.small[9], VALUES[t]))):
src/loftr/kv.py:8:        out = a.f32(bank)[:m, :]
src/loftr/kv.py:17:def activate(k, n, pe):
src/loftr/kv.py:24:        p = a.f32(KEYS[t])[:m, :]
src/loftr/kv.py:31:        v = a.f32(VALUES[t])[:m, :].rearrange("p (g c) -> p g c", g=4)
src/loftr/kv.py:37:def state(k, n, mark):
src/loftr/kv.py:43:            out = a.f32(h)[:, (g % 2) * 129:(g % 2) * 129 + 129]
src/loftr/kv.py:47:        p = a.f32(h)[:, 0:258].rearrange("p (g c) -> p g c", g=2)
src/loftr/mlp.py:5:def norm(k, n):
src/loftr/mlp.py:7:    half = [a.f32(5 + h)[:, 0:2 * NP].rearrange("p (b c) -> p b c", b=2) for h in range(2)]
src/loftr/mlp.py:13:    consts.warm(k, 1, 6)
src/loftr/mlp.py:17:    consts.warm(k, 1, 16)
src/loftr/mlp.py:21:    consts.warm(k, 1, 16)
src/loftr/mlp.py:23:def up(k, n):
src/loftr/mlp.py:27:        out = a.f32(1 + o % 4)[:, 0:NP]
src/loftr/mlp.py:38:def down(k, n):
src/loftr/mlp.py:44:        out = a.f32(5 + o // 2)[:, at:at + NP]
src/loftr/mlp.py:54:        src = a.f32(5 + o // 2)[:, (o % 2) * NP:(o % 2) * NP + NP]
src/loftr/state.py:3:def blank(k, n):
src/loftr/state.py:7:def gather(k):
src/loftr/state.py:9:def total(k, n):
src/loftr/state.py:11:    out = a.f32(0)[:, 0:260]
src/loftr/load.py:4:def weights(k, *names):
(52 lines in all)
~~~

Earlier lines showed attend.py 38 waiting for 16 on the semaphore passed as small[7] and latent.py 14 adding 16. Whether another wait covers the lat0 copy was not shown. Question, from attend.py 38: what does context wait for before lat0 is read?

~~~text
$ cat -n src/dsdec/attend.py | sed -n '1,55p'
1	from src.common import softmax, stream
2	from src.dsdec.config import NEW, PAST, SCALE, SPANS
3	from src.dsdec.load import WUV
4	BANKS = ((4, 5), (6, 7))
5	def pack(k, n):
6	    for h, (copy, sem) in enumerate(((k.nc.vector.tensor_copy, k.dve), (k.nc.scalar.copy, k.act))):
7	        src = k.a.qall[:].rearrange("p r (c h) b -> p h c b r", h=2)[:, h]
8	        copy(k.a.qpad[:].rearrange("p c b (r h) -> p h c b r", h=2)[:, h, :, :, 0:8], src).then_inc(sem, 1)
9	    return n._replace(act=n.act + 1, dve=n.dve + 1)
10	def spans(k, t):
11	    return [k.a.f32(BANKS[t][s])[0:96, 0:m] for s, (at, m) in enumerate(SPANS)]
12	def scores(k, n, t, s):
13	    nc, a = k.nc, k.a
14	    at, m = SPANS[s]
15	    for c in range(5):
16	        for i in range(3):
17	            b, p = 3 * t + i, 128 if c < 4 else 64
18	            keys = a.latT[:, b, c, at:at + m] if c < 4 else a.rotT[:, b, at:at + m]
19	            ins = nc.tensor.matmul(a.f32(BANKS[t][s])[32 * i:32 * i + 32, 0:m], a.qpad[0:p, c, b, :], keys, start=c == 0, stop=c == 4)
20	    ins.then_inc(k.pe, 1)
21	    return n._replace(pe=n.pe + 1)
22	def weights(k, n, t, dve):
23	    return softmax.powers(k, n, spans(k, t), [k.a.P[:, t, at:at + m] for at, m in SPANS], k.a.smx[:, t, :], SCALE, dve)
24	def turn(k, n, t, dve):
25	    nc, a = k.nc, k.a
26	    bank = a.bf(2 + t)
27	    nc.tensor.wait_ge(k.dve, dve)
28	    for j, at in enumerate(PAST):
29	        nc.tensor.transpose(bank[:, j * 96:j * 96 + 96], a.P[:, t, at:at + 128], a.ident[0:96, 0:96])
30	    nc.tensor.transpose(bank[0:1, 384:480], a.P[:, t, NEW:NEW + 1], a.ident[0:96, 0:96]).then_inc(k.pe, 1)
31	    engine, copy, sem = ((nc.vector, nc.vector.tensor_copy, k.dve), (nc.scalar, nc.scalar.copy, k.act))[t]
32	    engine.wait_ge(k.pe, n.pe + 1)
33	    copy(a.PT[:, t, 0:4, :].rearrange("p j c -> p (j c)"), bank[:, 0:384]).then_inc(sem, 1)
34	    copy(a.PT[0:1, t, 4, :], bank[0:1, 384:480]).then_inc(sem, 1)
35	    return n._replace(pe=n.pe + 1, **({"act": n.act + 2} if t else {"dve": n.dve + 2}))
36	def context(k, n, new):
37	    nc, a = k.nc, k.a
38	    nc.tensor.wait_ge(new, 16)
39	    for t in range(2):
40	        nc.tensor.wait_ge(k.act if t else k.dve, n.act if t else n.dve)
41	        for c in range(4):
42	            for i in range(3):
43	                b, col = 3 * t + i, slice(32 * i, 32 * i + 16)
44	                out = a.f32(c // 2)[:, (c % 2) * 96 + b * 16:(c % 2) * 96 + b * 16 + 16]
45	                for j in range(4):
46	                    nc.tensor.matmul(out, a.lat[:, b, j, c * 128:c * 128 + 128], a.PT[:, t, j, col], start=j == 0, stop=False)
47	                ins = nc.tensor.matmul(out, a.lat0[0:1, b, c * 128:c * 128 + 128], a.PT[0:1, t, 4, col], start=False, stop=True)
48	            if t and c % 2:
49	                ins.then_inc(k.pe, 1)
50	    for h, (engine, copy, sem) in enumerate(((nc.scalar, nc.scalar.copy, k.act), (nc.vector, nc.vector.tensor_copy, k.dve))):
51	        engine.wait_ge(k.pe, n.pe + h + 1)
52	        copy(a.ctxT[:, 2 * h:2 * h + 2, :].rearrange("p c n -> p (c n)"), a.f32(h)[:, 0:192]).then_inc(sem, 1)
53	    return n._replace(pe=n.pe + 2, act=n.act + 1, dve=n.dve + 1)
54	def mix(k, n, mark):
55	    nc, a = k.nc, k.a
~~~

The grep showed latent.py 14 as the scalar queue's copy into lat0 with an increment of 16. Whether the tensor engine is ordered behind that copy by a different wait is not shown. Question, from latent.py 14: what follows the copy in latent.run?

~~~text
$ cat -n src/dsdec/latent.py | sed -n '1,40p'
1	from src.common.ops import AF, OP
2	from src.dsdec.config import NEW
3	def run(k, n, sent):
4	    nc, a = k.nc, k.a
5	    kv = a.kvall[:].rearrange("b r c -> b (r c)")
6	    nc.scalar.activation(out=a.latn[:, 0:512], in_=kv[:, 0:512], func=AF.Square, accum_out=a.lsq[:, 0:1]).then_inc(k.act, 1)
7	    nc.scalar.wait_ge(k.act, n.act + 1)
8	    nc.scalar.activation(out=a.lsq[:, 1:2], in_=a.lsq[:, 0:1], func=AF.Ln, scale=1 / 512, bias=a.eps[0:6, 1:2]).then_inc(k.act, 1)
9	    nc.scalar.wait_ge(k.act, n.act + 2)
10	    nc.scalar.activation(out=a.lsq[:, 2:3], in_=a.lsq[:, 1:2], func=AF.Exp, scale=-0.5).then_inc(k.act, 1)
11	    nc.vector.wait_ge(k.act, n.act + 3)
12	    nc.vector.scalar_tensor_tensor(a.latn[:, 0:512], kv[:, 0:512], a.lsq[:, 2:3], a.gc[:], OP.mult, OP.mult).then_inc(k.dve, 1)
13	    nc.scalar.wait_ge(k.dve, n.dve + 1)
14	    nc.scalar.dma_start(out=a.lat0[:], in_=a.latn[:, 0:512]).then_inc(sent, 16)
15	    nc.tensor.transpose(a.bf(0)[0:64, 24:30], kv[:, 512:576], a.ident[0:6, 0:6])
16	    nc.tensor.wait_ge(k.dve, n.dve + 1)
17	    for c in range(4):
18	        ins = nc.tensor.transpose(a.bf(0)[:, c * 6:c * 6 + 6], a.latn[:, c * 128:c * 128 + 128], a.ident[0:6, 0:6])
19	    ins.then_inc(k.pe, 1)
20	    nc.vector.wait_ge(k.pe, n.pe + 1)
21	    nc.vector.tensor_copy(a.krt[:], a.bf(0)[0:64, 24:30]).then_inc(k.dve, 1)
22	    nc.tensor.wait_ge(k.dve, n.dve + 2)
23	    nc.tensor.matmul(a.f32(1)[0:64, 0:6], a.turn[:], a.krt[:], start=True, stop=True).then_inc(k.pe, 1)
24	    nc.vector.tensor_copy(a.latT[:, :, :, NEW], a.bf(0)[:, 0:24].rearrange("p (c b) -> p b c", c=4)).then_inc(k.dve, 1)
25	    nc.vector.wait_ge(k.pe, n.pe + 2)
26	    nc.vector.tensor_copy(a.rotT[:, :, NEW], a.f32(1)[0:64, 0:6]).then_inc(k.dve, 1)
27	    return n._replace(pe=n.pe + 2, act=n.act + 3, dve=n.dve + 4)
~~~

The call order in schedule.py after the change and the sections that hold latent.run and attend.context were not fully printed. Question, from lines 100 and 116 of schedule.py: which section lists lat0 in its tiles?

~~~text
$ cat -n src/schedule.py | sed -n '14,93p'
14	    done = {(k.fin[i], CLOSERS): k.a.pick(names, banks)}
15	    done |= {(k.mark[m], value): k.a.pick(name, "") for m, value, name in ready}
16	    return k.tc.tile_critical(name=f"section{i}", done=done)
17	def first(k):
18	    with section(k, 0, "01234567", "ident ones5 ones10 ones11 e0 eps edge x vr1 vr1b brow vc1 xh st1 mv1 rs1 hT neg ek kk vv qT sn sd wk wv wq wo wmup wmdown "
19	                 "vr2 vr2b vc2 gl diag vr3 gc csb", (0, 4, "ssend")):
20	        load.start(k)
21	        n = consts.fixed(k, START)
22	        k.nc.tensor.wait_ge(k.dve, 1)
23	        consts.warm(k, 3, 60)
24	        load2.vectors(k)
25	        load3.vectors(k)
26	        n = h = norm.run(k, n)
27	        n = t0 = kv.project(k, n, 0, h)
28	        n = taps = load2.taps(k, n)
29	        n = t1 = kv.project(k, n, 1, h)
30	        n = kv.activate(k, n, (t0.pe, t1.pe))
31	        n = kv.state(k, n, k.mark[0])
32	        n = query.project(k, n)
33	        n = load2.columns(k, n)
34	        n = load.columns(k, n)
35	        n = consts.means(k, n)
36	        n = state.blank(k, n)
37	        n = conv.diagonals(k, n, (0, 1), taps.act)
38	        consts.warm(k, 3, 24)
39	        close(k, n, k.fin[0])
40	    return n
41	def second(k, n):
42	    with section(k, 1, "01234567", "ident e0 ones5 eps edge sall sn sd qT neg mixT x brow wo x1b mu1 c1 c1q rs2 h2 vc1 vc2 diag wmup hid1 wmdown wup wdown wsq wex y0c y0o "
43	                 "vr3 vc3 csb cs turn"):
44	        n = load3.columns(k, n)
45	        n = conv.diagonals(k, n, range(2, 8), 0)
46	        n = t = state.total(k, n)
47	        n = query.mix(k, n)
48	        q = n
49	        n = o = oproj.run(k, n)
50	        n = mlp.norm(k, n)
51	        n = u = mlp.up(k, n)
52	        n = load3.turn(k, n)
53	        n = mlp.down(k, n)
54	        stream.run(k, load2.WUP, load2.second(k, t.pe, (q.pe, o.pe, u.pe, n.pe)))
55	        n = conv.edges(k, n)
56	        close(k, n, k.fin[1])
57	    return n
58	def third(k, n):
59	    with section(k, 2, "01234567", "ident eps diag y0c y0o y0r ub mu2 ones10 c2 c2q rs3 h3 vc2 wup hid2 wdown yT ysum ysb wsq wq3 wkv wuk wukT lat latT qs qpad ones5",
60	                 (1, 3, "e2s")):
61	        n = c = conv.run(k, n)
62	        n = t = out.turn(k, n)
63	        n = norm2.run(k, n, c.pe)
64	        n = load3.blank(k, n)
65	        n = ffn.up(k, n)
66	        stream.run(k, load3.WQ, load3.early(k))
67	        n = out.copy(k, n, t.pe)
68	        n = ffn.down(k, n)
69	        n = gate.squeeze(k, n, k.mark[1])
70	        n = cache.keys(k, n)
71	        n = cache.latents(k, n, 0, ((3, 5, 7), (4, 6, 1)), ((k.act, n.act), (k.dve, n.dve)))
72	        close(k, n, k.fin[2])
73	    return n
74	def fourth(k, n):
75	    with section(k, 3, "01234567", "ident eps e2r sq sqb vc2 gl wex x3f x3 yT y0o y1T y1r x3q xg vc3 r3 r3c ones10 wq3 wkv qn qr turn wukT lat rot latT rotT wgate wupg",
76	                 (2, 1, "kvs"), (3, 2, "qs")):
77	        n = e = gate.excite(k, n)
78	        n = gate.forward(k, n)
79	        n = query3.norm(k, n)
80	        n = load3.pads(k, n)
81	        stream.run(k, load3.LAT + 2, load3.fourth(k, (k.pe, e.pe)))
82	        n = q = query3.project(k, n, k.mark[2])
83	        n = query3.absorb(k, n, k.mark[3])
84	        n = o = out2.own(k, n)
85	        n = cache.latents(k, n, 3, ((2, 3, 4), (5, 6, 0)), ((k.act, q.act), (k.dve, q.dve), (k.mark[2], 1), (k.mark[3], 2)))
86	        n = cache.rotary(k, n, (7, 3, 5))
87	        n = out2.turn(k, n, o.dve)
88	        close(k, n, k.fin[3])
89	    return n
90	def fifth(k, n):
91	    with section(k, 4, "01234567", "ident eps qall qpad kvall latn lsq gc krt turn latT rotT lat0 P smx PT lat ctxT wuv wo3 wupg fall", (4, 1, "mixs")) as here:
92	        n = final.blank(k, n)
93	        n = p = attend.pack(k, n)
~~~

The schedule lines to 93 did not reach latent.run and attend.context; section 4 lists lat0 in its tiles. norm.py and kv.py show banks 6 and 7 without later users in section 0. Question, from attend.py 38 and load.py 23-29: which small index do the two calls pass after the change, and do kernel-wide small users include index 10?

~~~text
$ grep -rnE 'small|latent\.run|attend\.context|sem_clear|clear_sem|reset' src
src/citri/load.py:12:    consts.rows(k.nc.gpsimd, k.small[1], k.a.vr2, [k.ins["citri_taps0"]])
src/citri/load.py:13:    consts.rows(k.nc.gpsimd, k.small[2], k.a.vr2b, [k.ins["citri_" + v] for v in ("g_a0", "b_a0", "b_up0", "b_down0", "b_sq0", "b_ex0", "ls0")])
src/citri/load.py:15:    k.nc.tensor.wait_ge(k.small[1], 16)
src/citri/load.py:19:    k.nc.tensor.wait_ge(k.small[2], 112)
src/schedule.py:97:        n = latent.run(k, n, k.small[7])
src/schedule.py:113:        n = attend.context(k, n, k.small[7])
src/common/consts.py:32:    engine.dma_start(out=k.a.edge[:], in_=masks[bass.ds(pid, 1), :, :].rearrange("o p f -> (o p) f")).then_inc(k.small[4], 16)
src/common/kernel.py:12:        self.small = [tc.alloc_semaphore(f"small{i}") for i in range(11)]
src/loftr/norm.py:9:        nc.vector.wait_ge(k.small[5 + t], (16, 48)[t])
src/loftr/norm.py:34:    nc.tensor.wait_ge(k.small[0], 32)
src/loftr/query.py:8:    nc.tensor.wait_ge(k.small[7], 96)
src/loftr/kv.py:7:    for i, (w, sem, bank) in enumerate(((a.wk, k.small[8], KEYS[t]), (a.wv, k.small[9], VALUES[t]))):
src/loftr/kv.py:19:    nc.vector.wait_ge(k.small[4], 16)
src/loftr/kv.py:20:    nc.scalar.wait_ge(k.small[4], 16)
src/loftr/load.py:13:        sp.dma_start(out=a.x[first:first + n, tile, :], in_=x[bass.ds(at, n), :]).then_inc(k.small[5 + tile], 16)
src/loftr/load.py:15:    consts.rows(act, k.small[0], a.vr1, [ins["loftr_g_a"], ins["loftr_b_a"]])
src/loftr/load.py:17:    for i, (sem, w, b) in enumerate(((k.small[8], "w_k", "b_k"), (k.small[9], "w_v", "b_v"))):
src/loftr/load.py:23:    bias(sp, k.small[7], 2, "b_q")
src/loftr/load.py:24:    bias(sp, k.small[7], 3, "b_o")
src/loftr/load.py:26:    consts.rows(sp, k.small[7], a.vr1b, [ins["loftr_" + v] for v in ("g_m", "b_m", "b_mup", "b_mdown")])
src/loftr/load.py:29:    k.nc.tensor.wait_ge(k.small[7], 96)
src/dsdec/load.py:6:    consts.rows(pool, k.small[3], a.vr3, [ins["dsdec_g_a"], ins["dsdec_g_m"]])
src/dsdec/load.py:7:    pool.dma_start(out=a.gc[:], in_=ins["dsdec_g_c"].rearrange("(o c) -> o c", o=1).broadcast_to([6, 512])).then_inc(k.small[3], 16)
src/dsdec/load.py:10:            pool.dma_start(out=a.csb[32 * h:32 * h + 32, i:i + 1], in_=ins[name].rearrange("o c -> c o")).then_inc(k.small[3], 16)
src/dsdec/load.py:12:    k.nc.tensor.wait_ge(k.small[3], 112)
src/dsdec/load.py:20:    nc.vector.wait_ge(k.small[3], 112)
~~~

The earlier lines of schedule.py stopped at 93, inside fifth. Which calls lie between latent.run and attend.context was not shown. Question, from lines 90-93: what stands between those calls, and does the tensor engine get any wait on the lat0 copy there other than the one passed in?

~~~text
$ cat -n src/schedule.py | sed -n '90,122p'
90	def fifth(k, n):
91	    with section(k, 4, "01234567", "ident eps qall qpad kvall latn lsq gc krt turn latT rotT lat0 P smx PT lat ctxT wuv wo3 wupg fall", (4, 1, "mixs")) as here:
92	        n = final.blank(k, n)
93	        n = p = attend.pack(k, n)
94	        stream.run(k, load3.WUV, load3.fifth(k, (k.dve, p.dve)))
95	        k.nc.tensor.wait_ge(k.act, p.act)
96	        k.nc.tensor.wait_ge(k.dve, p.dve)
97	        n = latent.run(k, n, k.small[7])
98	        at = []
99	        for t in range(2):
100	            for s in (1, 0):
101	                if t == 0 and s == 0:
102	                    k.nc.tensor.wait_ge(k.dve, n.dve)
103	                n = attend.scores(k, n, t, s)
104	            at.append((n.pe, n.pe - 1))
105	        shifted = []
106	        for t in range(2):
107	            n = softmax.shift(k, n, attend.spans(k, t), k.a.smx[:, t, :], SCALE, at[t])
108	            shifted.append(n.dve)
109	        for t in range(2):
110	            n = w = attend.weights(k, n, t, shifted[t])
111	            n = d = softmax.divide(k, n, k.a.P[:, t, :], k.a.smx[:, t, :], w.act)
112	            n = attend.turn(k, n, t, d.dve)
113	        n = attend.context(k, n, k.small[7])
114	        n = attend.mix(k, n, k.mark[4])
115	        close(k, n, k.fin[4])
116	    return n, here
117	def run(k):
118	    n = first(k)
119	    state.gather(k)
120	    n = second(k, n)
121	    n = third(k, n)
122	    gate.gather(k)
~~~

Before a bank is chosen, state.blank and the end of section 0 need checking. The grep of src/loftr showed state.py names bank 0 in total. Question, from schedule.py 36: does state.blank touch a bank, and which engines and counts does it use?

~~~text
$ cat -n src/loftr/state.py | sed -n '1,30p'
1	from src.common import exchange
2	from src.common.ops import AF
3	def blank(k, n):
4	    k.nc.gpsimd.memset(k.a.sn[:], 0.0).then_inc(k.pool, 1)
5	    k.nc.gpsimd.memset(k.a.sd[:], 0.0).then_inc(k.pool, 1)
6	    return n._replace(pool=n.pool + 2)
7	def gather(k):
8	    exchange.broadcast(k.tc, (k.a.sall[:], k.a.ssend[:].rearrange("p g c -> p (g c)"), exchange.GATHER))
9	def total(k, n):
10	    nc, a = k.nc, k.a
11	    out = a.f32(0)[:, 0:260]
12	    for r in range(8):
13	        ins = nc.tensor.matmul(out, a.ident[:], a.sall[:, r, :], start=r == 0, stop=r == 7)
14	    ins.then_inc(k.pe, 1)
15	    p = out.rearrange("p (g c) -> p g c", g=4)
16	    nc.scalar.wait_ge(k.pe, n.pe + 1)
17	    nc.vector.wait_ge(k.pe, n.pe + 1)
18	    nc.scalar.activation(out=a.sd[0:64, :, 0:64], in_=p[0:64, :, 64:65].broadcast_to([64, 4, 64]), func=AF.Copy).then_inc(k.act, 1)
19	    nc.vector.tensor_copy(a.sd[64:128, :, 64:128], p[64:128, :, 0:1].broadcast_to([64, 4, 64])).then_inc(k.dve, 1)
20	    nc.scalar.activation(out=a.sn[0:64, :, 0:64], in_=p[0:64, :, 0:64], func=AF.Copy).then_inc(k.act, 1)
21	    nc.vector.tensor_copy(a.sn[64:128, :, 64:128], p[64:128, :, 1:65]).then_inc(k.dve, 1)
22	    return n._replace(pe=n.pe + 1, act=n.act + 2, dve=n.dve + 2)
~~~

state.blank works on the gpsimd engine alone and touches no bank; it is called after load.columns (schedule.py 36 and 34). Bank 7 has no open reader at load.columns because state's tensor wait on n.act covers the scalar copies of kv.activate; schedule.py 97 and 113 pass small[7]. Question, from the warm calls added in citri norm: which banks do the lines of src/citri name, so that warm on banks 2 and 6 can be weighed?

~~~text
$ grep -rnE 'f32\(|bf\(|warm\(|norms\.|BANKS|^def ' src/citri
src/citri/norm.py:4:def run(k, n, pe):
src/citri/norm.py:11:    consts.warm(k, 2, 8)
src/citri/norm.py:14:    n = norms.mean(k, n, a.ones10[:], 2, 128, [a.ub[:, b, :] for b in range(8)], a.mu2[:])
src/citri/norm.py:15:    consts.warm(k, 6, 24)
src/citri/norm.py:17:    n = norms.center(k, n, [(src, a.c2[:, b, c], a.mu2[:, c], m) for i in range(3) for src, b, c, m in conv.parts(a, i)],
src/citri/norm.py:19:    n = norms.deviation(k, n, a.ones10[:], 3, 128, [(a.c2q[:, b, :], n.act - 2 + b // 3) for b in range(8)], a.eps[:, 1:2], a.rs3[:])
src/citri/norm.py:20:    consts.warm(k, 6, 18)
src/citri/norm.py:22:    return norms.scale(k, n, a.c2, a.rs3[:], a.h3, ((0, 1, 2, 3), (4, 5, 6, 7)), a.vc2[:, g:g + 8], a.vc2[:, s:s + 8])
src/citri/gate.py:5:def squeeze(k, n, mark):
src/citri/gate.py:14:    out = a.f32(0)[:, 0:1]
src/citri/gate.py:21:def gather(k):
src/citri/gate.py:23:def excite(k, n):
src/citri/gate.py:31:        ins = nc.tensor.matmul(a.f32(1)[:, o:o + 1], a.wex[:, o * 128:o * 128 + 128], a.sqb[:], start=True, stop=True)
src/citri/gate.py:34:    nc.vector.tensor_tensor(a.gl[:, 1, :], a.f32(1)[:, 0:8], a.vc2[:, VEC["b_ex"]:VEC["b_ex"] + 8], OP.add).then_inc(k.dve, 1)
src/citri/gate.py:41:def forward(k, n):
src/citri/conv.py:3:BANKS = (0, 1, 7)
src/citri/conv.py:4:def diagonals(k, n, blocks, act):
src/citri/conv.py:11:def edges(k, n):
src/citri/conv.py:22:def run(k, n):
src/citri/conv.py:25:        out = a.f32(BANKS[b // 3])[:, (b % 3) * CONV_N:(b % 3 + 1) * CONV_N]
src/citri/conv.py:31:def parts(a, i):
src/citri/conv.py:33:    bank = a.f32(BANKS[i])[:, 0:m * CONV_N].rearrange("p (b c) -> p b c", b=m)
src/citri/ffn.py:5:def up(k, n):
src/citri/ffn.py:8:        out = a.f32(o % 4)[:, 0:128]
src/citri/ffn.py:21:def down(k, n):
src/citri/ffn.py:25:        out = a.f32(4 + o % 4)[:, 0:128]
src/citri/load.py:4:def second(k, start, counts):
src/citri/load.py:11:def vectors(k):
src/citri/load.py:14:def taps(k, n):
src/citri/load.py:18:def columns(k, n):
src/citri/out.py:3:def own(k, n):
src/citri/out.py:8:def turn(k, n, dve):
src/citri/out.py:12:        ins = nc.tensor.transpose(a.bf(1)[:, b * 128:b * 128 + 128], a.y1T[:, b, :], a.ident[:])
src/citri/out.py:15:    nc.scalar.copy(a.y1r[:], a.bf(1)).then_inc(k.act, 1)
src/citri/out.py:17:def send(k):
~~~

The src/citri lines show warm on bank 2 before mean in the same bank, and warm on bank 6 twice, while conv uses banks 0, 1 and 7. The third section calls loftr's out.turn before and out.copy after that warm. Question, from schedule.py 62 and 67: which banks do out.turn and out.copy use?

~~~text
$ cat -n src/loftr/out.py | sed -n '1,30p'
1	from src.common import exchange
2	from src.common.ops import AF
3	def turn(k, n):
4	    nc, a = k.nc, k.a
5	    for t, m in ((0, 128), (1, 32)):
6	        for b in range(4):
7	            ins = nc.tensor.transpose(a.bf(4 + t)[:m, b * 128:b * 128 + 128], a.y0o[:, b, t * 128:t * 128 + m], a.ident[:])
8	        ins.then_inc(k.pe, 1)
9	    return n._replace(pe=n.pe + 2)
10	def copy(k, n, pe):
11	    for t, m in ((0, 128), (1, 32)):
12	        k.nc.vector.wait_ge(k.pe, pe - 1 + t)
13	        k.nc.vector.tensor_copy(k.a.y0r[:m, t, :], k.a.bf(4 + t)[:m, 0:512]).then_inc(k.dve, 1)
14	    return n._replace(dve=n.dve + 2)
15	def send(k):
16	    every = k.nc.dram_tensor("y0_every", [1280, 512], k.a.y0r.dtype)
17	    places = [[(every[96 + 116 * r:212 + 116 * r, :], k.a.y0r[0:116, 0, :]), (every[12 * r:12 * r + 12, :], k.a.y0r[116:128, 0, :]),
18	               (every[1024 + 32 * r:1056 + 32 * r, :], k.a.y0r[0:32, 1, :])] for r in range(8)]
19	    for dst, src in places[0]:
20	        k.nc.sync.dma_start(out=dst, in_=src)
21	    exchange.to_rank0(k.tc, "y0", places, every[:, :])
22	    return every
~~~

The loftr out.py lines show turn and copy use banks 4 and 5, so they share nothing with warm on banks 2 and 6. For load.columns, bank 7 was last read by kv.activate, and state waits for those counts. The small[7] sharing stays open. Question: does the check pass with vr1b turned in bank 7?

The message names a PsumBankConflict on bank 4: the tensor engine's transpose of vr1b (load.py 30, consts.turn) against the vector engine's read of bank 4 in query.project (query.py 18), where the tensor engine is synchronized through DVE #22 and the read is #25. The change moved query.project to banks 4 and 5 and load.columns behind it, turned in bank 4. After project the tensor engine waits for small[2] and small[7], which the DMAs of the vectors raise, and turn adds no wait, so the transpose may run while query.py 18 or 24 still reads. In bank 7 the last readers are the scalar copies of the values of tile 1 in kv.activate, and state waits for n.act before the tensor engine goes on.

~~~diff
--- a/src/loftr/load.py
+++ b/src/loftr/load.py
@@ -27,5 +27,5 @@
     stream.run(k, WO, weights(k, "w_o", "w_mup", "w_mdown"))
 def columns(k, n):
     k.nc.tensor.wait_ge(k.small[7], 96)
-    return consts.turn(k, n, k.a.vr1b, 20, 4, k.a.vc1[:, 8:28])
+    return consts.turn(k, n, k.a.vr1b, 20, 7, k.a.vc1[:, 8:28])
 
~~~

The bank 4 conflict should be gone, and section 0 likely runs through. The check likely passes; the risk that remains is the wait for 16 on small[7] in attend.context, which the 96 of the loads already meets, so a race on lat0 could still be reported there.

~~~text
tile_stack_loftr_citri_dsdec.py: 34 modules, 1348 lines
E   concourse.bass_interp.WorkerRaceCondition: Worker process crashed during simulation: 2 (exit code 1), 3 (exit code 1), 4 (exit code 1), 5 (exit code 1), 6 (exit code 1), 7 (exit code 1), 8 (exit code 1)
E   Worker 2 raised bass_rust.RaceCondition: Single-core race (core 1)
E   READ(timed_kernel/lat0_152) without proper synchronization with prior op WRITE(timed_kernel/lat0_152) that updates small7 to 112, but this READ only waited on small7 >= 96. The prior op is SDMA packets on HWDGE queue of Activation (qActDynamicHW) engines 0,1,2,3,4,5 (#6 on engine 0).
E   Prior Instruction I-2572 : ACT DMACopy wait:S[DMAHOSTGEN0_88]>=16 out=[dt.bfloat16@timed_kernel/lat0_152_set:[[3072, 1], [512, 6], [1, 512]]] in=[dt.bfloat16@timed_kernel/latn_150_set:[[576, 6], [1, 1], [1, 512]]] queue=qActDynamicHW mode=Copy oob_is_err=True cce_op=AluOpType.bypass single_packet=False ant_dge_precooked=False  update:S[small7]+=16 layer=timed_kernel
E   Current Instruction I-2701 :  PE Matmult wait:S[mark0]>=4 out=[dt.float32@bank0_set:[[512, 128], [1, 16]]] in=[dt.bfloat16@timed_kernel/PT_156_set+384:[[960, 1], [1, 16]], dt.bfloat16@timed_kernel/lat0_152_set:[[3072, 1], [1, 128]]] start_tensor_calc=False stop_tensor_calc=True tile_size=(32, 128) tile_position=(0, 0)  layer=timed_kernel
E   Prior WRITE AP: PhysicalAccessPattern(ap=[[3072, 1], [512, 6], [1, 512]], offset=0, dtype=dt.bfloat16, dynamic_ap_info=None, memref='timed_kernel/lat0_152', memsetref='timed_kernel/lat0_152_set', shape_register=None, bass_ap=None)
E   Current READ AP: PhysicalAccessPattern(ap=[[3072, 1], [1, 128]], offset=0, dtype=dt.bfloat16, dynamic_ap_info=None, memref='timed_kernel/lat0_152', memsetref='timed_kernel/lat0_152_set', shape_register=None, bass_ap=None)
E   Shadow view of prior WRITE:1554
E   Shadow view of current READ:1663
E   Prior Instruction Traceback:
E     File "test_sim_stack_loftr_citri_dsdec.py", line 1161, in test_tile_stack_loftr_citri_dsdec
E       _rtest()
E     File "test_sim_stack_loftr_citri_dsdec.py", line 867, in test_tile_stack_loftr_citri_dsdec
E       _ret = tile_stack_loftr_citri_dsdec_kernel(tc, ins, outs)
E     File "src/main.py:8, in tile_stack_loftr_citri_dsdec_kernel
E       schedule__run(common_kernel__Kernel(tc, ins, outs))
E     File "src/schedule.py:127, in schedule__run
E       n, here = schedule__fifth(k, n)
E     File "src/schedule.py:97, in schedule__fifth
E       n = dsdec_latent__run(k, n, k.small[7])
E     File "src/dsdec/latent.py:14, in dsdec_latent__run
E       nc.scalar.dma_start(out=a.lat0[:], in_=a.latn[:, 0:512]).then_inc(sent, 16)
E   Current Instruction Traceback:
E     File "test_sim_stack_loftr_citri_dsdec.py", line 1161, in test_tile_stack_loftr_citri_dsdec
E       _rtest()
E     File "test_sim_stack_loftr_citri_dsdec.py", line 867, in test_tile_stack_loftr_citri_dsdec
E       _ret = tile_stack_loftr_citri_dsdec_kernel(tc, ins, outs)
E     File "src/main.py:8, in tile_stack_loftr_citri_dsdec_kernel
E       schedule__run(common_kernel__Kernel(tc, ins, outs))
E     File "src/schedule.py:127, in schedule__run
E       n, here = schedule__fifth(k, n)
E     File "src/schedule.py:113, in schedule__fifth
E       n = dsdec_attend__context(k, n, k.small[7])
E     File "src/dsdec/attend.py:47, in dsdec_attend__context
E       ins = nc.tensor.matmul(out, a.lat0[0:1, b, c * 128:c * 128 + 128], a.PT[0:1, t, 4, col], start=False, stop=True)
E   caused by RuntimeError: in instruction I-2701: OpDebugInfo(OpDebugInfoData { op_name: None, tensorizer_id: None, filename: Some("tile_stack_loftr_citri_dsdec.py"), lineno: Some(611), bass_funcname: Some("dsdec_attend__context"), kernel_name: Some("test_tile_stack_loftr_citri_dsdec:timed_kernel"), 
E   (The other workers' errors are in this exception's `raised`, and on stderr.)
1 failed
~~~

The check did not pass with vr1b in bank 7: no bank 4 conflict is printed, and the run now stops at the lat0 read in attend.context, the small[7] hazard of the verdict. The grep for small over src showed no use of small[10], which kernel.py 12 allocates. Question: does the check pass when latent.run and attend.context share small[10]?

The message names a race on lat0: the DMA at latent.py 14 raises small7 to 112, but the matmul at attend.py 47 only waited for small7 >= 96. The change has load.start add 96 to small[7]: two biases (load.py 23-24) and four rows (load.py 26) at 16 each, all awaited by the tensor engine at query.py 8 and load.py 29. Section 4 still hands the same semaphore to latent.run and attend.context (schedule.py 97 and 113), where the wait for 16 (attend.py 38) dates from a count that began at zero. With 96 already there it passes at once, so nothing orders the matmul behind the copy into lat0. Kernel.py 12 allocates small[10], which the grep over src shows without a user; there the count begins at zero.

~~~diff
--- a/src/schedule.py
+++ b/src/schedule.py
@@ -94,7 +94,7 @@
         stream.run(k, load3.WUV, load3.fifth(k, (k.dve, p.dve)))
         k.nc.tensor.wait_ge(k.act, p.act)
         k.nc.tensor.wait_ge(k.dve, p.dve)
-        n = latent.run(k, n, k.small[7])
+        n = latent.run(k, n, k.small[10])
         at = []
         for t in range(2):
             for s in (1, 0):
@@ -110,7 +110,7 @@
             n = w = attend.weights(k, n, t, shifted[t])
             n = d = softmax.divide(k, n, k.a.P[:, t, :], k.a.smx[:, t, :], w.act)
             n = attend.turn(k, n, t, d.dve)
-        n = attend.context(k, n, k.small[7])
+        n = attend.context(k, n, k.small[10])
         n = attend.mix(k, n, k.mark[4])
         close(k, n, k.fin[4])
     return n, here
~~~

The lat0 race should be gone, because the wait for 16 on small[10] can be met by the copy at latent.py 14 alone. The check likely passes; code after attend.context has not yet been seen to run with the change, which is the remaining risk.

~~~text
tile_stack_loftr_citri_dsdec.py: 34 modules, 1348 lines
Relative error of output 0 in the simulator: 2.847e-03
Relative error of output 1 in the simulator: 3.360e-03
Relative error of output 2 in the simulator: 4.694e-03
1 passed
~~~

The fix was run again with one part left out at a time (lines of the changed kernel):
- src/loftr/load.py:30: needed; without it: E   concourse.bass_interp.WorkerRaceCondition: Worker process crashed during simulation: 1 (exit code 1), 2 (exit code 1), 3 (exit code 1), 4 (exit code 1), 5 (exit code 1), 6 (exit code 1), 7 (exit c
- src/schedule.py:97: needed; without it: E   concourse.bass_interp.DeadlockException: Deadlock detected!
- src/schedule.py:113: needed; without it: E   concourse.bass_interp.WorkerRaceCondition: Worker process crashed during simulation: 1 (exit code 1), 2 (exit code 1), 3 (exit code 1), 4 (exit code 1), 5 (exit code 1), 6 (exit code 1), 7 (exit c

## Why

The change had two faults, and the runs separate them. First, load.columns turned vr1b in bank 4 after query.project, with no tensor wait on the vector reads of that bank in between; the first run reported PsumBankConflict. With bank 7 alone changed, that report gave way to RaceCondition on lat0: the loads in src/loftr/load.py had already raised small[7] to 96, so the wait for 16 in attend.context did not cover the copy in latent.py that raises it to 112. With small[10] in both calls the check passed.

The first try slipped by leaving the shared small[7] in place, where 96 already met the wait for 16.

In these runs, a bank with unordered earlier reads and a wait already met by earlier loads failed; a bank without unordered reads and a semaphore those loads did not raise held.

Read before the verdict: src/common/consts.py:1-60, src/citri/load.py:1-40, src/loftr/query.py:1-60, src/schedule.py:1-80, src/loftr/kv.py:1-75, src/common/arena.py:1-79, src/citri/conv.py:1-70, src/common/arena.py:78-120.
